# Will this change to a Trainium2 kernel pass its check?

The kernel runs 3 model parts in a row (beit, qwen317, starcoder3) on the 8 cores of one Trainium2 chip. It is written with Tile and Bass and kept as a source tree under src/, which a build step joins into one file. The check builds it, runs it in the instruction-level simulator with the race detector on, and compares the outputs with a reference. The source before the change passes.

## The change

~~~diff
--- a/src/beit/attn.py
+++ b/src/beit/attn.py
@@ -9,7 +9,7 @@
     return (s["a_pa"], (u + 1) // 4) if u % 4 == 3 else (s["a_pd"], u + 1 - (u + 1) // 4)
 def pe(k):
     nc, s, p, pT, v = k.nc.tensor, k.sem, k.sb("b_p"), k.sb("b_pT"), k.sb("b_v")
-    clock.spin(k, 3, 6)
+    clock.spin(k, 3, 3)
     nc.wait_ge(s["l_z"], 2)
     nc.wait_ge(s["l_qe"], 3 * TILES)
     nc.wait_ge(s["l_ve"], TILES)
--- a/src/beit/ln1.py
+++ b/src/beit/ln1.py
@@ -1,13 +1,13 @@
 from src.beit import fold, load
 from src.beit.config import FT, TILES
-from src.common import clock, consts, stream
+from src.common import clock, stream
 from src.common.counts import ROOT_LN1, STAT_LN1
 from src.common.kit import ACT, ADD, MUL, SUB
 SEMS = ("l_z", "l_st", "l_hn", "l_tr", "l_ev", "l_qk", "l_v", "l_qe", "l_ve")
 def dve(k):
     nc, s = k.nc.vector, k.sem
     x, bn, mv = k.sb("b_x"), k.sb("b_bn"), k.sb("b_mv")
-    for i in range(TILES + 4):
+    for i in range(TILES + 3):
         if i < TILES:
             stream.landed(k, nc, load.X[i])
             for c in range(2):
@@ -19,15 +19,12 @@
             normalize(k, 0)
         if 2 <= i <= TILES:
             normalize(k, i - 1)
+        if i == 2:
+            fold.bias_dve(k)
         if i == 3:
-            fold.bias_dve(k)
-        if i == 4:
             fold.value_dve(k)
-        if i == TILES + 3:
-            consts.vecs_dve(k, 1)
-            consts.vecs_dve(k, 2)
-        if i >= 4:
-            n = i - 4
+        if i >= 3:
+            n = i - 3
             nc.wait_ge(s["l_v"], n + 1)
             if n == 0:
                 nc.wait_ge(s["w_d"], 5)
@@ -48,12 +45,12 @@
         if i < TILES:
             nc.wait_ge(s["stat"], STAT_LN1 + i + 1)
             nc.activation(k.sb("b_rs")[:, i : i + 1], k.sb("b_mv")[:, i, 1:2], ACT.Sqrt, bias=k.sb("eps6")[:]).then_inc(s["root"], 1)
+        if i != 1 and i <= TILES:
+            n = max(i - 1, 0)
+            nc.wait_ge(s["l_tr"], n + 1)
+            nc.activation(hT[:, :, n * 128 : (n + 1) * 128], k.bank_bf(n % 2).rearrange("p (j t) -> p j t", j=FT), ACT.Copy).then_inc(s["l_ev"], 1)
         if i == 0:
             fold.scale_act(k)
-        if 2 <= i <= TILES + 1:
-            n = i - 2
-            nc.wait_ge(s["l_tr"], n + 1)
-            nc.activation(hT[:, :, n * 128 : (n + 1) * 128], k.bank_bf(n % 2).rearrange("p (j t) -> p j t", j=FT), ACT.Copy).then_inc(s["l_ev"], 1)
         if i >= 3:
             n = i - 3
             ps, at = k.bank(4 + n % 2), slice(n * 128, (n + 1) * 128)
@@ -77,13 +74,8 @@
         if i == 0:
             fold.bias_pe(k)
             clock.spin(k, 2, 4)
-        if i == 3:
+        if i == 2:
             fold.value_pe(k)
-        if i == TILES:
-            nc.wait_ge(s["w_d"], 5)
-            consts.pe(k, 1)
-            consts.pe(k, 2)
-            clock.spin(k, 3, 4)
         if i >= 1:
             n = i - 1
             if n == 0:
--- a/src/beit/load.py
+++ b/src/beit/load.py
@@ -2,15 +2,20 @@
 from src.beit.config import ORDER, SLOT, TILES
 from src.common.consts import VECS, column
 from src.common.kit import ADD, MUL
-WQKV, BV, SMALL, TOEP, WO, WUP, WDOWN, END = 1, 8, 9, 16, 17, 19, 20, 21
-X = (0, 4, 5, 6, 7)
+WQKV, BV, TOEP, WO, WUP, SMALL, WDOWN, END = 2, 8, 9, 10, 12, 13, 20, 21
+X = (0, 1, 5, 6, 7)
 SEMS = ("b_pre", "b_ga")
 def first_loads(k):
     x, wq = k.ins["beit_x"], k.sb("b_wqkv")
     tiles = [(k.sb("b_x")[:, i, :], x[i * 128 : (i + 1) * 128, :], None) for i in range(TILES)]
     weights = [(wq[:, n, :, :], by_eight(k.ins[f"beit_w_{name}"][:, :]), None) for n, name in enumerate(("q", "k", "v"))]
-    out = tiles[:1] + weights + tiles[1:]
+    out = tiles[:2] + weights + tiles[2:]
     out.append((k.sb("b_bv")[:], k.ins["beit_b_v"][:].partition_broadcast(128), None))
+    bias = k.ins["beit_pos_bias"]
+    out.append((k.sb("b_toep")[:], bass.AP(bias[:, :].tensor, 0, [[1, 128], [1279, 2], [1, 1152]]), None))
+    wo = rows(k, "beit_w_o")
+    out += [(k.sb("b_wo")[:, j : j + 4, :], wo[:, j : j + 4, :], None) for j in (0, 4)]
+    out.append((k.sb("b_wup")[:], rows(k, "beit_w_up"), None))
     assert len(out) == SMALL
     return out
 def loads(k, pid):
@@ -19,11 +24,6 @@
     for i in ORDER:
         a = SLOT[i]
         out.append((k.sb("b_xown")[a * 16 : (a + 1) * 16, :], x[bass.ds(pid * 16 + i * 128, 16), :], None))
-    bias = k.ins["beit_pos_bias"]
-    out.append((k.sb("b_toep")[:], bass.AP(bias[:, :].tensor, 0, [[1, 128], [1279, 2], [1, 1152]]), None))
-    wo = rows(k, "beit_w_o")
-    out += [(k.sb("b_wo")[:, j : j + 4, :], wo[:, j : j + 4, :], None) for j in (0, 4)]
-    out.append((k.sb("b_wup")[:], rows(k, "beit_w_up"), None))
     out.append((k.sb("b_wdown")[:], rows(k, "beit_w_down"), (("l_qe", 3 * TILES), ("l_ve", TILES))))
     assert len(out) == END - SMALL
     return out
--- a/src/common/counts.py
+++ b/src/common/counts.py
@@ -1,4 +1,4 @@
-SEMS = ("root", "flip", "stat", "sent", "first_sent", "end1", "end2", "end3", "end4", "end5")
+SEMS = ("root", "flip", "stat", "sent", "first_sent", "end2", "end3", "end4", "end5")
 ROOT_LN1, ROOT_LN2, ROOT_QIN, ROOT_QK, ROOT_QMLP, ROOT_STAR = 0, 5, 6, 8, 10, 12
 STAT_LN1, STAT_LN2, STAT_QMLP, STAT_STAR = 0, 5, 6, 8
 
--- a/src/main.py
+++ b/src/main.py
@@ -48,21 +48,20 @@
         k.y0_all = nc.dram_tensor("y0_all", [640, 1024], BF)
         k.y1_all = nc.dram_tensor("y1_all", [256, 2048], BF)
         k.sem = sems.take(tc, LOCAL, REMOTE)
-        used = [n for n in plan.tensors if n not in (*second.FIRST_USED, *third.FIRST_USED, *fourth.FIRST_USED)]
-        end1, end2, end3, end4, end5 = (k.sem[f"end{n}"] for n in (1, 2, 3, 4, 5))
-        with tc.tile_critical(name="attention", done={(end1, 1): k.memory(used)}):
+        used = [n for n in plan.tensors if n not in (*third.FIRST_USED, *fourth.FIRST_USED)]
+        end2, end3, end4, end5 = (k.sem[f"end{n}"] for n in (2, 3, 4, 5))
+        with tc.tile_critical(name="layers", done={(end2, 1): k.memory(used), (end2, 2): [k.y0_all[:, :], k.y1_all[:, :]]}):
             first.sp(k)
+            second.sp(k)
             first.pe(k)
+            second.pe(k)
             first.act(k)
+            second.act(k)
             first.dve(k)
+            second.dve(k)
             first.pool(k)
+            second.pool(k)
         rank = nc.partition_id([mybir.EngineType.SP, mybir.EngineType.Activation])
-        with tc.tile_critical(name="hidden", done={(end2, 1): k.memory(second.USED), (end2, 2): [k.y0_all[:, :], k.y1_all[:, :]]}):
-            second.sp(k)
-            second.pe(k)
-            second.act(k)
-            second.dve(k)
-            second.pool(k)
         with tc.If(rank == 0):
             nc.sync.dma_start(out=outs[0][:, :], in_=k.y0_all[:, :], max_dma_last_dim=1024)
             nc.sync.dma_start(out=outs[1][:, :], in_=k.y1_all[:, :], max_dma_last_dim=1024)
--- a/src/qwen/load.py
+++ b/src/qwen/load.py
@@ -1,23 +1,23 @@
 from src.beit.load import END as BEIT_END, rows
 from src.common.kit import MUL
 WQ = BEIT_END
-WGU = WQ + 1
+WKV = WQ + 1
+WGU = WKV + 2
 WO = WGU + 4
-WKV = WO + 1
-WGU2 = WKV + 2
+WGU2 = WO + 1
 WDOWN = WGU2 + 2
 END = WDOWN + 6
 GATE_UP = (WGU, WGU + 1, WGU + 2, WGU + 3, WGU2, WGU2 + 1)
-SEMS = ("q_small_in",)
+SEMS = ("q_small_in", "q_gain")
 def loads(k):
     mixed, normed, handed, joined = (("a_in", 80),), (("h_in1", 16),), (("y_in1", 16), ("ss_in1", 16)), (("h2_in0", 16),)
     def projection(name, lo, n, credits):
         return k.sb("q_wqkv")[:, :, lo : lo + n], rows(k, f"qwen317_w_{name}"), credits
     def gate_up(c, n, credits):
         return k.sb("q_wgu")[:, c, :, n * 256 : (n + 1) * 256], rows(k, f"qwen317_w_{('gate', 'up')[n]}")[:, :, c * 256 : (c + 1) * 256], credits
-    out = [projection("q", 0, 256, None), gate_up(0, 0, None), gate_up(0, 1, None), gate_up(1, 0, mixed), gate_up(1, 1, mixed),
-           (k.sb("q_wo")[:], rows(k, "qwen317_w_o"), normed), projection("k", 256, 128, normed), projection("v", 384, 128, normed),
-           gate_up(2, 0, handed), gate_up(2, 1, handed)]
+    out = [projection("q", 0, 256, None), projection("k", 256, 128, None), projection("v", 384, 128, None), gate_up(0, 0, None),
+           gate_up(0, 1, mixed), gate_up(1, 0, mixed), gate_up(1, 1, mixed), (k.sb("q_wo")[:], rows(k, "qwen317_w_o"), mixed),
+           gate_up(2, 0, normed), gate_up(2, 1, normed)]
     down = rows(k, "qwen317_w_down")
     out += [(k.sb("q_wdown")[:, m, :], down[:, m, :], handed if m < 3 else joined) for m in range(6)]
     assert len(out) == END - WQ
@@ -27,11 +27,17 @@
     for n, name in enumerate(("cos", "sin")):
         k.nc.sync.dma_start(out=k.sb("q_cs")[:, :, n, :], in_=k.ins[f"qwen317_{name}"][:, :].rearrange("(a p) c -> p a c", p=128)).then_inc(s, 16)
     for n, name in enumerate(("qn", "kn")):
-        k.nc.sync.dma_start(out=k.sb("q_gn")[:, n, :], in_=k.ins[f"qwen317_g_{name}"][:].partition_broadcast(128)).then_inc(s, 16)
+        k.nc.sync.dma_start(out=k.sb("q_gnrow")[0:1, n * 128 : (n + 1) * 128], in_=k.ins[f"qwen317_g_{name}"][:].unsqueeze(0)).then_inc(s, 16)
+def gains_pe(k):
+    k.nc.tensor.wait_ge(k.sem["q_small_in"], 64)
+    k.nc.tensor.matmul(k.bank(1)[:, 0:256], k.sb("ones")[0:1, :], k.sb("q_gnrow")[0:1, :], start=True, stop=True).then_inc(k.sem["q_gain"], 1)
+def gains_dve(k):
+    k.nc.vector.wait_ge(k.sem["q_gain"], 1)
+    k.nc.vector.tensor_copy(k.sb("q_gn")[:].rearrange("p n c -> p (n c)"), k.bank(1)[:, 0:256]).then_inc(k.sem["q_gain"], 1)
 def tables_pool(k):
     nc, cs, gn, tab = k.nc.gpsimd, k.sb("q_cs"), k.sb("q_gn"), k.sb("q_tab")
     nc.wait_ge(k.sem["o_d"], 13)
-    nc.wait_ge(k.sem["q_small_in"], 64)
+    nc.wait_ge(k.sem["q_gain"], 2)
     for t in range(4):
         half = slice(0, 64) if t in (0, 3) else slice(64, 128)
         for n, heads in enumerate((slice(0, 2), slice(2, 3))):
--- a/src/qwen/plan.py
+++ b/src/qwen/plan.py
@@ -13,6 +13,7 @@
     assert end <= ACTS + 40_960
     attn3, end = stack(ACTS + 45_568, ("b_hg", (128, 2, 256), BF), ("q_mixT", (128, 2, 2, 128), BF))
     attn4, end = stack(ACTS + 49_152, ("q_tab", (128, 2, 4, 3, 64), F32))
+    gains, _ = stack(ACTS + 56_064, ("q_gnrow", (1, 256), BF))
     recv, end = stack(W1 + 35_328, ("q_recv_o", (128, 2, 2048), BF))
     assert end == W2
     recv2, _ = stack(W2, ("q_recv", (128, 2, 2048), BF))
@@ -25,5 +26,5 @@
                       *mlp.ROWS, ("r_sq", (128, 2, 256), F32), ("r_g", (128, 2, 384), F32), ("r_tok", (128, 2, 64), F32), ("r_rs", (128, 2, 16), F32),
                       ("s_mom", (128, 2, 48), F32), ("s_h", (128, 2, 384), BF))
     assert end <= ACTS + 58_880, end - ACTS
-    return weights + early + attn + attn2 + attn3 + attn4 + recv + recv2 + wide + turned + inputs + tok + part + acts
+    return weights + early + attn + attn2 + attn3 + attn4 + gains + recv + recv2 + wide + turned + inputs + tok + part + acts
 
--- a/src/sections/first.py
+++ b/src/sections/first.py
@@ -17,6 +17,9 @@
     clock.spin(k, 2, 3)
     b_ln1.pe(k)
     b_attn.pe(k)
+    consts.pe(k, 1)
+    consts.pe(k, 2)
+    q_load.gains_pe(k)
     b_oproj.pe(k)
     b_mlp.up_pe(k)
     for a in range(5):
@@ -77,9 +80,12 @@
     consts.dve(k)
     b_ln1.zeros_dve(k)
     b_ln1.dve(k)
+    b_attn.dve(k)
+    consts.vecs_dve(k, 1)
+    consts.vecs_dve(k, 2)
     consts.dve_late(k)
     b_load.small_dve(k)
-    b_attn.dve(k)
+    q_load.gains_dve(k)
     b_oproj.dve(k)
     for a in range(5):
         b_mlp.down_dve(k, a)
@@ -111,8 +117,8 @@
 def pool(k):
     consts.pool(k)
     b_fold.scale_pool(k)
+    b_attn.pool(k)
     b_oproj.residual_pool(k)
-    b_attn.pool(k)
     b_oproj.pool(k)
     q_load.tables_pool(k)
     for a in range(5):
@@ -130,10 +136,7 @@
     stream.issue(k, b_load.first_loads(k), 0)
     consts.loads(k, k.nc.sync, 1)
     consts.loads(k, k.nc.sync, 2)
+    q_load.small_sp(k)
     stream.issue(k, b_load.loads(k, k.nc.sync.partition_id()), b_load.SMALL)
-    q_load.small_sp(k)
     stream.issue(k, q_load.loads(k), b_load.END, b_load.END)
-    for name, count in (("x_o", 8), ("t_a", 9), ("x_d", 3), ("x_ed", 4), ("x_ea", 4), ("h2_in0", 16)):
-        k.nc.sync.wait_ge(k.sem[name], count)
-    k.nc.sync.nop().then_inc(k.sem["end1"], 1)
 
--- a/src/sections/second.py
+++ b/src/sections/second.py
@@ -6,9 +6,6 @@
 from src.star import mlp as s_mlp
 from src.star import norm as s_norm
 Q, S = q_mlp.M, s_mlp.M
-FIRST_USED = ("q_hx0", "q_hx1", "m_tok", "s_hx0", "s_hx1", "s_bup", "q_recv", "q_y1T", "q_y1", "m_hid", "m_silu", "s_mom", "s_t", "s_h", "s_h_all", "s_wup", "s_wdown", "s_bd", "s_res", "s_part", "s_recv", "s_xa", "s_xb", "s_xr")
-USED = (*FIRST_USED, "b_y0", "ident", "pick", "ones", "ones32", "twos32", "eps5", "eps6", "warm", "vecs2", "b_y0T", "q_recv_o", "q_h2T", "q_h2_all", "q_wgu", "q_wdown", "q_part", "q_x1T",
-        "r_sq", "r_g", "r_tok", "r_rs")
 def pe(k):
     q_mlp.up_pe(k, 0, lambda: q_oproj.sum_pe(k, 1))
     q_oproj.square_pe(k, 1)
~~~

## Review

The diff moves engine calls in first.py, merges the two critical sections and adds a gains matmul to bank 1. What order do the engines follow in src/sections/first.py, and what now stands around consts.pe, gains_pe and the b_attn calls?

~~~text
$ cat -n src/sections/first.py | sed -n '10,89p'
10	from src.qwen import load as q_load
11	from src.qwen import oproj as q_oproj
12	from src.qwen import qkv as q_qkv
13	def pe(k):
14	    k.nc.tensor.wait_ge(k.sem["c_pool"], 4)
15	    clock.spin(k, 3, 6)
16	    consts.pe(k, 0)
17	    clock.spin(k, 2, 3)
18	    b_ln1.pe(k)
19	    b_attn.pe(k)
20	    b_oproj.pe(k)
21	    b_mlp.up_pe(k)
22	    for a in range(5):
23	        b_mlp.down_pe(k, a)
24	        if a in (2, 3):
25	            b_tail.reduce_pe(k, a - 2)
26	        if a in (3, 4):
27	            b_tail.square_pe(k, a - 3)
28	    q_qkv.pe(k, 0, 0, 16)
29	    for a in (2, 3, 4):
30	        b_tail.reduce_pe(k, a)
31	    q_qkv.pe(k, 1, 0, 8)
32	    q_attn.turn_pe(k, 0)
33	    q_qkv.pe(k, 1, 8, 12)
34	    q_attn.scores_pe(k, 0)
35	    q_qkv.pe(k, 1, 12, 16)
36	    q_attn.weights_pe(k, 0)
37	    q_attn.mix_pe(k, 0)
38	    q_oproj.pe(k, 0, 0, 2)
39	    q_attn.turn_pe(k, 1)
40	    q_oproj.pe(k, 0, 2, 4)
41	    q_attn.scores_pe(k, 1)
42	    q_attn.weights_pe(k, 1)
43	    q_attn.mix_pe(k, 1)
44	    q_oproj.sum_pe(k, 0)
45	    q_oproj.pe(k, 1, 0, 2)
46	    q_oproj.square_pe(k, 0)
47	    q_oproj.pe(k, 1, 2, 4)
48	    for a in range(5):
49	        b_tail.rows_pe(k, a)
50	def act(k):
51	    b_load.gains(k, k.nc.scalar)
52	    consts.loads(k, k.nc.scalar, 0)
53	    b_ln1.act(k)
54	    b_attn.act(k)
55	    b_oproj.act(k)
56	    b_mlp.up_act(k)
57	    for a in range(5):
58	        b_mlp.down_act(k, a)
59	        if a in (2, 3):
60	            b_tail.square_act(k, a - 2)
61	        if a in (3, 4):
62	            b_tail.square_out(k, a - 3)
63	    k.warm("Sqrt", 5)
64	    q_qkv.root_act(k, 0)
65	    q_qkv.root_act(k, 1)
66	    q_qkv.empty_act(k, 0)
67	    q_attn.soft_act(k, 0)
68	    q_qkv.empty_act(k, 1)
69	    q_oproj.empty_act(k, 0)
70	    q_attn.soft_act(k, 1)
71	    k.warm("Sqrt", 2)
72	    q_oproj.rows_act(k, 0)
73	    q_oproj.empty_act(k, 1)
74	    for a in range(5):
75	        b_tail.rows_act(k, a)
76	def dve(k):
77	    consts.dve(k)
78	    b_ln1.zeros_dve(k)
79	    b_ln1.dve(k)
80	    consts.dve_late(k)
81	    b_load.small_dve(k)
82	    b_attn.dve(k)
83	    b_oproj.dve(k)
84	    for a in range(5):
85	        b_mlp.down_dve(k, a)
86	        if a in (2, 3):
87	            b_tail.reduce_dve(k, a - 2)
88	            b_tail.gain_dve(k, a - 2)
89	    q_qkv.order_dve(k, 0)
~~~

The lines show PE running b_attn.pe then b_oproj.pe, and DVE running b_attn.dve then b_oproj.dve; the diff inserts the constants and gains between them. Which banks does each file name, and where would the gains matmul in bank 1 meet other writers or readers?

~~~text
$ grep -rnE 'bank(_bf)?\(' src/beit
src/beit/tail.py:18:        mm = nc.matmul(bank(k, a)[:, j * 16 : (j + 1) * 16], k.sb("b_recv")[:, a, j * 128 : (j + 1) * 128], k.sb("pick")[:, 0:16], start=True, stop=True)
src/beit/tail.py:20:def bank(k, a):
src/beit/tail.py:21:    return k.bank((0, 1, 6, 7, 5)[a])
src/beit/tail.py:28:    nc.tensor_tensor(tmp, bank(k, a)[:, 0:128].rearrange("p (j q) -> p j q", q=16), scale, MUL).then_inc(s["t_d"], 1)
src/beit/tail.py:40:        mm = nc.matmul(k.bank(4 + a)[0:16, 0:1], k.sb("b_ysq")[:, a, j * 16 : (j + 1) * 16], k.sb("ones")[:, 0:1], start=j == 0, stop=j == FT - 1)
src/beit/tail.py:45:    nc.activation(k.sb("q_ss")[:, a : a + 1], k.bank(4 + a)[0:16, 0:1], ACT.Copy).then_inc(s["t_a"], 1)
src/beit/tail.py:65:    nc.transpose(k.bank_bf(a % 2)[:, 0:128], k.sb("b_y0T")[:, a, :], k.sb("ident")[:]).then_inc(s["t_p"], 1)
src/beit/tail.py:69:    nc.activation(k.sb("b_y0")[:, a, :], k.bank_bf(a % 2)[:, 0:128], ACT.Copy).then_inc(s["t_a"], 1)
src/beit/mlp.py:24:                    mm = nc.matmul(k.bank(2 * m + n)[:, 0 : (a1 - a0) * 128], k.sb("b_wup")[:, j, m * 128 : (m + 1) * 128], rhs, start=j == 0, stop=j == FT - 1)
src/beit/mlp.py:32:            nc.activation(k.sb("b_hidT")[:, m, a0 * 128 : a1 * 128], k.bank(2 * m + n)[:, 0 : (a1 - a0) * 128], ACT.Gelu_apprx_tanh,
src/beit/mlp.py:45:            mm = nc.matmul(k.bank(PAIR[a] + n), k.sb("b_hidT")[:, m, a * 128 : (a + 1) * 128], k.sb("b_wdown")[:, m, n * 512 : (n + 1) * 512], start=m == 0, stop=m == MT - 1)
src/beit/mlp.py:52:    nc.tensor_copy(k.sb("b_part")[:, a, 0:512], k.bank(PAIR[a])).then_inc(s["d_ed"], 1)
src/beit/mlp.py:58:    nc.activation(k.sb("b_part")[:, a, 512:1024], k.bank(PAIR[a] + 1), ACT.Copy).then_inc(s["d_ea"], 1)
src/beit/attn.py:24:            tr = nc.transpose(k.bank_bf(6)[:, c * 128 : (c + 1) * 128], p[:, u % DEPTH, c * 128 : (c + 1) * 128], k.sb("ident")[:])
src/beit/attn.py:33:            mm = nc.matmul(k.bank(7)[:, 0:64], pT[:, u % 2, c * 128 : (c + 1) * 128], v[:, c, head : head + 64], start=c == 0, stop=c == TILES - 1)
src/beit/attn.py:43:    return k.bank(2 * (u % DEPTH), 2)
src/beit/attn.py:58:                nc.tensor_copy(k.sb("b_pT")[:, u % 2, :], k.bank_bf(6)[:, 0:640]).then_inc(s["a_pd"], 1)
src/beit/attn.py:72:            nc.activation(k.sb("b_pT")[:, 1, :], k.bank_bf(6)[:, 0:640], ACT.Copy).then_inc(s["a_pa"], 1)
src/beit/attn.py:77:            nc.activation(k.sb("b_mix")[:, n // 2, n % 2 * 64 : n % 2 * 64 + 64], k.bank(7)[:, 0:64], ACT.Copy,
src/beit/fold.py:30:            mm = nc.matmul(k.bank(3)[:, n : n + 1], w[:, n, j, :], b[:, j : j + 1], start=j == 0, stop=j == FT - 1)
src/beit/fold.py:33:        mm = nc.matmul(k.bank(3)[0:1, 128:256], b[:, j : j + 1], w[:, 2, j, :], start=j == 0, stop=j == FT - 1)
src/beit/fold.py:38:    nc.matmul(k.bank(2)[:, 0:128], k.sb("b_one")[0:1, :], k.sb("b_vrow")[0:1, :], start=True, stop=True).then_inc(s["w_b"], 1)
src/beit/fold.py:49:    nc.tensor_scalar(k.sb("b_q8")[:], k.bank(3)[:, 0:1], column(k, "beit_b_q", 0), 0.125, ADD, MUL).then_inc(s["w_d"], 1)
src/beit/fold.py:50:    nc.tensor_scalar(k.sb("b_kb")[:], k.bank(3)[:, 1:2], column(k, "beit_b_k", 0), 0.0, ADD, ADD).then_inc(s["w_d"], 1)
src/beit/fold.py:51:    nc.tensor_copy(k.sb("b_vrow")[0:1, :], k.bank(3)[0:1, 128:256]).then_inc(s["w_d"], 1)
src/beit/fold.py:56:    nc.tensor_tensor(k.sb("b_bvb")[:], k.bank(2)[:, 0:128], k.sb("b_bv")[:], ADD).then_inc(s["w_d"], 1)
src/beit/ln1.py:34:            nc.tensor_tensor(k.sb("b_v")[:, n, :], k.bank(6 + n % 2)[:, 0:128], k.sb("b_bvb")[:], ADD).then_inc(s["l_ve"], 1)
src/beit/ln1.py:56:            nc.activation(hT[:, :, n * 128 : (n + 1) * 128], k.bank_bf(n % 2).rearrange("p (j t) -> p j t", j=FT), ACT.Copy).then_inc(s["l_ev"], 1)
src/beit/ln1.py:59:            ps, at = k.bank(4 + n % 2), slice(n * 128, (n + 1) * 128)
src/beit/ln1.py:75:                t = nc.transpose(k.bank_bf(i % 2)[:, j * 128 : (j + 1) * 128], h[:, i, j::FT], k.sb("ident")[:])
src/beit/ln1.py:100:                    out = k.bank(6 + n % 2)[:, 0:128] if m == 2 else k.bank(4 + n % 2)[:, m * 128 : (m + 1) * 128]
src/beit/oproj.py:17:    turn(nc, (k.bank_bf(0), k.bank_bf(1)), mixo, ident, s["o_p"])
src/beit/oproj.py:26:    turn(nc, (k.bank_bf(4), k.bank_bf(5)), h2, ident, s["o_p"], ((s["o_d"], 15), (s["o_a"], 2)))
src/beit/oproj.py:29:        t = nc.transpose(k.bank(6 + j // HALF)[:, j % HALF * OWN : (j % HALF + 1) * OWN], k.sb("b_x1")[:, j * 128 : (j + 1) * 128], k.sb("ident32")[0:OWN, 0:OWN])
src/beit/oproj.py:33:    return k.bank(n)[0:OWN, 0:QUARTER]
src/beit/oproj.py:53:    nc.tensor_copy(k.sb("b_mixT")[:, 0:HALF, :], k.bank_bf(0)[:, 0 : HALF * OWN].rearrange("p (j t) -> p j t", t=OWN)).then_inc(s["o_d"], 1)
src/beit/oproj.py:72:        nc.tensor_scalar(k.sb("b_h2T")[:, j, :], k.bank_bf(4)[:, j * OWN : (j + 1) * OWN], column(k, "beit_g_m", j), column(k, "beit_b_m", j), MUL, ADD).then_inc(s["o_d"], 1)
src/beit/oproj.py:75:        src = k.bank(6 + h)[:, 0 : HALF * OWN].rearrange("p (j a q) -> p a j q", j=HALF, q=16)
src/beit/oproj.py:83:    nc.activation(k.sb("b_mixT")[:, HALF:FT, :], k.bank_bf(1)[:, 0 : HALF * OWN].rearrange("p (j t) -> p j t", t=OWN), ACT.Copy).then_inc(s["o_a"], 1)
src/beit/oproj.py:90:        nc.activation(k.sb("b_h2T")[:, HALF + j, :], k.bank_bf(5)[:, j * OWN : (j + 1) * OWN], ACT.Identity,
~~~

The first listing of PE and DVE order does not show the constants themselves. In src/common/consts.py, which banks, semaphores and tiles do pe, vecs_dve and dve_late, which the diff moves past attention, and column use?

~~~text
$ cat -n src/common/consts.py | sed -n '1,80p'
1	from concourse import mybir
2	from src.common.kit import ADD, BF, F32, FREE
3	PACKS = (
4	    (("beit_b_q", 1), ("beit_b_k", 1)),
5	    (("beit_g_m", 8), ("beit_b_m", 8), ("beit_b_up", 4), ("beit_b_down", 8), ("beit_ls_m", 8)),
6	    (("qwen317_g_a", 16), ("qwen317_g_m", 16), ("starcoder3_g_m", 24), ("starcoder3_b_m", 24), ("starcoder3_b_up", 6)),
7	)
8	WIDTH = tuple(sum(n for _, n in pack) for pack in PACKS)
9	SEMS = ("c_pool", "c_d", "c_v0", "c_v1", "c_v2", "c_p")
10	VECS = (7, 8, 9)
11	PLACE = ((3, 600), (2, 0), (2, 64))
12	MASKED = -1e30
13	def rows():
14	    return [("ident", (128, 128), BF), ("flip", (128, 128), BF), ("pick", (128, 16), BF), ("spread", (128, 240), BF), ("ident32", (128, 128), F32), ("ones", (128, 128), BF),
15	            *((f"vecs{p}", (128, w), F32) for p, w in enumerate(WIDTH)),
16	            ("mask", (128, 128), BF), ("warm", (128, 8), F32), ("ones32", (128, 1), F32), ("twos32", (128, 1), F32), ("eps6", (128, 1), F32), ("eps5", (128, 1), F32)]
17	def column(k, name, j, n=1):
18	    for p, pack in enumerate(PACKS):
19	        at = 0
20	        for other, count in pack:
21	            if other == name:
22	                return k.sb(f"vecs{p}")[:, at + j : at + j + n]
23	            at += count
24	    raise KeyError(name)
25	def loads(k, engine, p):
26	    at = 0
27	    for name, n in PACKS[p]:
28	        src = k.ins[name][:].rearrange("(j f) -> j f", f=128)
29	        engine.dma_start(out=k.sb(f"vec_rows{p}")[at : at + n, :], in_=src).then_inc(k.sem[f"c_v{p}"], 16)
30	        at += n
31	def pool(k):
32	    nc, s = k.nc.gpsimd, k.sem["c_pool"]
33	    for name in ("ident", "flip", "mask"):
34	        nc.memset(k.sb(name)[:], 0.0).then_inc(s, 1)
35	    differ, least = mybir.AluOpType.not_equal, mybir.AluOpType.is_ge
36	    for n, (name, step, base, op, fill) in enumerate((("ident", -1, 0, differ, 1.0), ("flip", 1, -127, differ, 1.0), ("mask", -1, 0, least, MASKED))):
37	        t = k.sb(name)[:]
38	        nc.wait_ge(s, n + 1)
39	        nc.affine_select(out=t, in_=t, pattern=[[step, 128]], compare_op=op, fill=fill, base=base, channel_multiplier=1).then_inc(s, 1)
40	def dve(k):
41	    nc, s = k.nc.vector, k.sem
42	    for name, value in (("eps6", 1e-6), ("eps5", 1e-5), ("ones", 1.0), ("ones32", 1.0), ("twos32", 2.0), ("spread", 0.0)):
43	        nc.memset(k.sb(name)[:], value).then_inc(s["c_d"], 1)
44	def turned(k, p):
45	    return k.bank_bf(PLACE[p][0])[:, PLACE[p][1] : PLACE[p][1] + WIDTH[p]]
46	def vecs_dve(k, p):
47	    k.nc.vector.wait_ge(k.sem["c_p"], 3 if p else 1)
48	    k.nc.vector.tensor_copy(k.sb(f"vecs{p}")[:], turned(k, p)).then_inc(k.sem["c_d"], 1)
49	def dve_late(k):
50	    nc, s, ident = k.nc.vector, k.sem, k.sb("ident")
51	    nc.wait_ge(s["c_pool"], 4)
52	    nc.tensor_copy(k.sb("ident32")[:], ident[:]).then_inc(s["c_d"], 1)
53	    with k.nc.allow_low_precision("sums of zeros and one 1 are exact"):
54	        nc.tensor_reduce(k.sb("pick")[:], ident[:].rearrange("p (r q) -> p q r", q=16), axis=FREE, op=ADD).then_inc(s["c_d"], 1)
55	    nc.wait_ge(s["c_d"], 11)
56	    nc.tensor_copy(k.sb("spread")[:, 112:128], k.sb("pick")[:]).then_inc(s["c_d"], 1)
57	def pe(k, p):
58	    nc, s, n = k.nc.tensor, k.sem, WIDTH[p]
59	    nc.wait_ge(s["c_pool"], 4)
60	    nc.wait_ge(s[f"c_v{p}"], 16 * len(PACKS[p]))
61	    nc.transpose(turned(k, p), k.sb(f"vec_rows{p}")[0:n, :], k.sb("ident")[0:n, 0:n]).then_inc(s["c_p"], 1)
~~~

The constants turn into bank 2 (PLACE, consts.py line 11) and bank 1 is also written at oproj.py line 17 and by attention through bank(2 * (u % DEPTH), 2). Hazards: bank 2 or 1 overwritten while attention reads; bank 1 overwritten before gains_dve reads. What do PE, DVE and ACT wait for in oproj.py?

~~~text
$ cat -n src/beit/oproj.py | sed -n '1,80p'
1	from src.beit import load
2	from src.beit.config import FT, OWN, TILES
3	from src.common import clock, exchange, stream
4	from src.common.consts import column
5	from src.common.counts import ROOT_LN2, STAT_LN2
6	from src.common.kit import ACT, ADD, MUL, SUB
7	SEMS = ("o_p", "o_d", "o_a", "o_xb", "h_sent")
8	RESIDUAL = 19
9	QUARTERS, QUARTER = 4, 256
10	REMOTE = ("h_in0", "h_in1")
11	HALF = FT // 2
12	PIECE = 4
13	def pe(k):
14	    nc, s, ident, mixo, h2 = k.nc.tensor, k.sem, k.sb("ident"), k.sb("b_mixo"), k.sb("b_h2")
15	    clock.spin(k, 5, 10)
16	    nc.wait_ge(s["a_in"], exchange.LANDED * TILES)
17	    turn(nc, (k.bank_bf(0), k.bank_bf(1)), mixo, ident, s["o_p"])
18	    nc.wait_ge(s["o_d"], 1)
19	    nc.wait_ge(s["o_a"], 1)
20	    for n in range(QUARTERS):
21	        for j in range(FT):
22	            if n == 0 and j % HALF == 0:
23	                stream.landed(k, nc, load.WO + j // HALF)
24	            mm = nc.matmul(quarter(k, n), k.sb("b_mixT")[:, j, :], k.sb("b_wo")[:, j, n * QUARTER : (n + 1) * QUARTER], start=j == 0, stop=j == FT - 1)
25	        mm.then_inc(s["o_p"], 1)
26	    turn(nc, (k.bank_bf(4), k.bank_bf(5)), h2, ident, s["o_p"], ((s["o_d"], 15), (s["o_a"], 2)))
27	    nc.wait_ge(s["o_d"], 12)
28	    for j in range(FT):
29	        t = nc.transpose(k.bank(6 + j // HALF)[:, j % HALF * OWN : (j % HALF + 1) * OWN], k.sb("b_x1")[:, j * 128 : (j + 1) * 128], k.sb("ident32")[0:OWN, 0:OWN])
30	        if j % HALF == HALF - 1:
31	            t.then_inc(s["o_p"], 1)
32	def quarter(k, n):
33	    return k.bank(n)[0:OWN, 0:QUARTER]
34	def residual_pool(k):
35	    nc, s, xb = k.nc.gpsimd, k.sem["o_xb"], k.sb("b_xb")
36	    nc.wait_ge(k.sem["l_ve"], TILES)
37	    for n in range(7):
38	        stream.landed(k, nc, load.SMALL + n)
39	    nc.tensor_tensor(xb[:], k.sb("b_bo")[:], k.sb("b_lsa")[:], MUL).then_inc(s, 1)
40	    nc.wait_ge(s, 1)
41	    nc.tensor_tensor(xb[:], xb[:], k.sb("b_xown")[:], ADD).then_inc(s, 1)
42	def turn(nc, banks, src, ident, done, ready=None):
43	    for j in range(FT):
44	        if ready and j % HALF == 0:
45	            nc.wait_ge(*ready[j // HALF])
46	        t = nc.transpose(banks[j // HALF][:, j % HALF * OWN : (j % HALF + 1) * OWN], src[:, j * 128 : (j + 1) * 128], ident[0:OWN, 0:OWN])
47	        if j % HALF == HALF - 1:
48	            t.then_inc(done, 1)
49	def dve(k):
50	    nc, s, x1, xb = k.nc.vector, k.sem, k.sb("b_x1"), k.sb("b_xb")
51	    bn, mv, rs = k.sb("b_bn")[0:OWN], k.sb("b_mv")[0:OWN], k.sb("b_rs")[0:OWN]
52	    nc.wait_ge(s["o_p"], 1)
53	    nc.tensor_copy(k.sb("b_mixT")[:, 0:HALF, :], k.bank_bf(0)[:, 0 : HALF * OWN].rearrange("p (j t) -> p j t", t=OWN)).then_inc(s["o_d"], 1)
54	    nc.wait_ge(s["o_xb"], 2)
55	    for n in range(QUARTERS):
56	        at = slice(n * QUARTER, (n + 1) * QUARTER)
57	        nc.wait_ge(s["o_p"], 3 + n)
58	        nc.tensor_tensor(x1[:, at], quarter(k, n), k.sb("b_lsa")[:, at], MUL).then_inc(s["o_d"], 1)
59	        nc.wait_ge(s["o_d"], 3 * n + 2)
60	        nc.tensor_tensor(x1[:, at], x1[:, at], xb[:, at], ADD).then_inc(s["o_d"], 1)
61	        nc.wait_ge(s["o_d"], 3 * n + 3)
62	        nc.bn_stats(out=bn[:, n // 2, n % 2, :], in_=x1[:, at]).then_inc(s["o_d"], 1)
63	    nc.wait_ge(s["o_d"], 13)
64	    nc.bn_aggr(out=mv[:, 0, :], in_=bn[:, 0:2, :, :].rearrange("p a b c -> p (a b) c")).then_inc(s["stat"], 1)
65	    nc.wait_ge(s["root"], ROOT_LN2 + 1)
66	    nc.reciprocal(rs[:, 0:1], rs[:, 0:1]).then_inc(s["flip"], 1)
67	    nc.wait_ge(s["flip"], ROOT_LN2 + 1)
68	    nc.scalar_tensor_tensor(rs[:, 1:2], mv[:, 0, 0:1], -1.0, rs[:, 0:1], MUL, MUL).then_inc(s["o_d"], 1)
69	    nc.tensor_scalar(k.sb("b_h2")[:, 0:512], x1[:, 0:512], mv[:, 0, 0:1], rs[:, 0:1], SUB, MUL).then_inc(s["o_d"], 1)
70	    nc.wait_ge(s["o_p"], 7)
71	    for j in range(HALF):
72	        nc.tensor_scalar(k.sb("b_h2T")[:, j, :], k.bank_bf(4)[:, j * OWN : (j + 1) * OWN], column(k, "beit_g_m", j), column(k, "beit_b_m", j), MUL, ADD).then_inc(s["o_d"], 1)
73	    for h in range(2):
74	        nc.wait_ge(s["o_p"], 9 + h)
75	        src = k.bank(6 + h)[:, 0 : HALF * OWN].rearrange("p (j a q) -> p a j q", j=HALF, q=16)
76	        out = k.sb("b_xbT")[:, :, h * HALF : (h + 1) * HALF, :]
77	        for a in range(TILES):
78	            bias = k.sb("b_bdl")[:, h * HALF : (h + 1) * HALF].unsqueeze(2).to_broadcast([128, HALF, 16])
79	            nc.tensor_tensor(out[:, a, :, :], src[:, a, :, :], bias, ADD).then_inc(s["o_d"], 1)
80	def act(k):
~~~

The grep on banks shows attention holding pairs of banks from 2 * (u % DEPTH) at attn.py line 43. How deep is DEPTH, and what does the last PE instruction of attention wait for, so that banks 1 and 2 are free when consts.pe and gains_pe follow?

~~~text
$ cat -n src/beit/attn.py | sed -n '1,80p'
1	from src.beit import load
2	from src.beit.config import ORDER, TILES
3	from src.common import clock, exchange, stream
4	from src.common.kit import ACT, FREE, MAX
5	UNITS, DEPTH = 2 * TILES, 3
6	SEMS = ("a_s", "a_max", "a_exp", "a_rec", "a_pt", "a_pd", "a_pa", "a_av", "a_mix", "a_sent")
7	REMOTE = ("a_in",)
8	def emptied(s, u):
9	    return (s["a_pa"], (u + 1) // 4) if u % 4 == 3 else (s["a_pd"], u + 1 - (u + 1) // 4)
10	def pe(k):
11	    nc, s, p, pT, v = k.nc.tensor, k.sem, k.sb("b_p"), k.sb("b_pT"), k.sb("b_v")
12	    clock.spin(k, 3, 6)
13	    nc.wait_ge(s["l_z"], 2)
14	    nc.wait_ge(s["l_qe"], 3 * TILES)
15	    nc.wait_ge(s["l_ve"], TILES)
16	    stream.landed(k, nc, load.TOEP)
17	    for u in range(DEPTH):
18	        scores(k, u)
19	    for u in range(UNITS):
20	        nc.wait_ge(s["a_exp"], u + 1)
21	        if u:
22	            nc.wait_ge(*emptied(s, u - 1))
23	        for c in range(TILES):
24	            tr = nc.transpose(k.bank_bf(6)[:, c * 128 : (c + 1) * 128], p[:, u % DEPTH, c * 128 : (c + 1) * 128], k.sb("ident")[:])
25	        tr.then_inc(s["a_pt"], 1)
26	        if u + DEPTH < UNITS:
27	            scores(k, u + DEPTH)
28	        nc.wait_ge(*emptied(s, u))
29	        if u:
30	            nc.wait_ge(s["a_mix"], u)
31	        head = u % 2 * 64
32	        for c in range(TILES):
33	            mm = nc.matmul(k.bank(7)[:, 0:64], pT[:, u % 2, c * 128 : (c + 1) * 128], v[:, c, head : head + 64], start=c == 0, stop=c == TILES - 1)
34	        mm.then_inc(s["a_av"], 1)
35	def scores(k, u):
36	    nc, i, head = k.nc.tensor, ORDER[u // 2], u % 2
37	    ps, u0 = banks(k, u), 512 - 128 * i
38	    for lo, hi in ((0, 512), (512, 640)):
39	        nc.matmul(ps[:, lo:hi], k.sb("flip")[:], k.sb("b_toep")[:, head, u0 + lo : u0 + hi], start=True, stop=False)
40	        mm = nc.matmul(ps[:, lo:hi], k.sb("b_qT")[:, head, i * 128 : (i + 1) * 128], k.sb("b_kT")[:, lo:hi], start=False, stop=True)
41	    mm.then_inc(k.sem["a_s"], 1)
42	def banks(k, u):
43	    return k.bank(2 * (u % DEPTH), 2)
44	def dve(k):
45	    nc, s = k.nc.vector, k.sem
46	    for u in range(-2, UNITS):
47	        if u + 2 < UNITS:
48	            n = u + 2
49	            nc.wait_ge(s["a_s"], n + 1)
50	            nc.tensor_reduce(k.sb("b_nmax")[:, n : n + 1], banks(k, n)[:, 0:640], axis=FREE, op=MAX, negate=True).then_inc(s["a_max"], 1)
51	        if u >= 0:
52	            nc.wait_ge(s["a_exp"], u + 1)
53	            nc.reciprocal(k.sb("b_rec")[:, u : u + 1], k.sb("b_sum")[:, u : u + 1]).then_inc(s["a_rec"], 1)
54	            if u % 4 != 3:
55	                nc.wait_ge(s["a_pt"], u + 1)
56	                if u >= 2:
57	                    nc.wait_ge(s["a_av"], u - 1)
58	                nc.tensor_copy(k.sb("b_pT")[:, u % 2, :], k.bank_bf(6)[:, 0:640]).then_inc(s["a_pd"], 1)
59	def act(k):
60	    nc, s = k.nc.scalar, k.sem
61	    for u in range(UNITS + 2):
62	        if u < UNITS:
63	            nc.wait_ge(s["a_max"], u + 1)
64	            if u >= DEPTH:
65	                nc.wait_ge(s["a_pt"], u - DEPTH + 1)
66	            nc.activation(k.sb("b_p")[:, u % DEPTH, :], banks(k, u)[:, 0:640], ACT.Exp, bias=k.sb("b_nmax")[:, u : u + 1],
67	                          accum_out=k.sb("b_sum")[:, u : u + 1]).then_inc(s["a_exp"], 1)
68	        if 1 <= u <= UNITS and u % 4 == 0:
69	            n = u - 1
70	            nc.wait_ge(s["a_pt"], n + 1)
71	            nc.wait_ge(s["a_av"], n - 1)
72	            nc.activation(k.sb("b_pT")[:, 1, :], k.bank_bf(6)[:, 0:640], ACT.Copy).then_inc(s["a_pa"], 1)
73	        if u >= 2:
74	            n = u - 2
75	            nc.wait_ge(s["a_av"], n + 1)
76	            nc.wait_ge(s["a_rec"], n + 1)
77	            nc.activation(k.sb("b_mix")[:, n // 2, n % 2 * 64 : n % 2 * 64 + 64], k.bank(7)[:, 0:64], ACT.Copy,
78	                          scale=k.sb("b_rec")[:, n : n + 1]).then_inc(s["a_mix"], 1)
79	def pool(k):
80	    for a in range(TILES):
~~~

attn.py lines 20 and 66 close banks 0 to 5 after attention: PE has waited a_exp 10, past every reduce and exponent read. Bank 1 remains: oproj.py line 16 waits a_in, then line 17 overwrites it with no o_d wait. Does Pool's send in attn.py depend on DVE work after attention?

~~~text
$ cat -n src/beit/attn.py | sed -n '79,100p'
79	def pool(k):
80	    for a in range(TILES):
81	        k.nc.gpsimd.wait_ge(k.sem["a_mix"], 2 * a + 2)
82	        exchange.scatter(k, k.sb("b_mixo")[a * 16 : (a + 1) * 16, :], k.sb("b_mix")[:, a, :], "R (S q) f -> S q (R f)", "a_in", "a_sent")
~~~

The bank grep named tail.py lines 65 and 69 as writer and reader of bank_bf(a % 2), the last PE and ACT work of first.py. With end1 gone, which waits still order tail's bank readers against whatever second.py starts?

~~~text
$ cat -n src/beit/tail.py | sed -n '32,85p'
32	    nc, s = k.nc.scalar, k.sem
33	    nc.wait_ge(s["t_d"], 2 * a + 2)
34	    nc.activation(k.sb("b_ysq")[:, a, :], k.sb("b_y0T")[:, a, :], ACT.Square).then_inc(s["t_a"], 1)
35	def square_pe(k, a):
36	    nc, s = k.nc.tensor, k.sem
37	    nc.wait_ge(s["t_a"], a + 1)
38	    nc.wait_ge(s["d_ea" if a else "d_ed"], 3)
39	    for j in range(FT):
40	        mm = nc.matmul(k.bank(4 + a)[0:16, 0:1], k.sb("b_ysq")[:, a, j * 16 : (j + 1) * 16], k.sb("ones")[:, 0:1], start=j == 0, stop=j == FT - 1)
41	    mm.then_inc(s["t_p"], 1)
42	def square_out(k, a):
43	    nc, s = k.nc.scalar, k.sem
44	    nc.wait_ge(s["t_p"], a + 3)
45	    nc.activation(k.sb("q_ss")[:, a : a + 1], k.bank(4 + a)[0:16, 0:1], ACT.Copy).then_inc(s["t_a"], 1)
46	def gain_dve(k, a):
47	    nc, s = k.nc.vector, k.sem
48	    nc.wait_ge(s["t_d"], 2 * a + 2)
49	    out = k.sb("b_hg")[:, a, :].rearrange("p (n c) -> p n c", n=2)
50	    for n in range(2):
51	        op = nc.tensor_tensor(rows.tiles(out[:, n, :]), rows.tiles(k.sb("b_y0T")[:, a, :]), rows.each_token(column(k, "qwen317_g_a", 8 * n, 8), 8), MUL)
52	    op.then_inc(s["t_g"], 1)
53	def early_pool(k, a):
54	    k.nc.gpsimd.wait_ge(k.sem["t_g"], a + 1)
55	    exchange.spread(k, k.sb("q_h_all")[:, a, :, :], k.sb("b_hg")[:, a, :], "R p t -> S p R t", f"y_in{a}", "y_sent")
56	def square_pool(k, a):
57	    k.nc.gpsimd.wait_ge(k.sem["t_a"], a + 3)
58	    exchange.spread(k, k.sb("q_ss_all")[:, a : a + 1], k.sb("q_ss")[:, a : a + 1], "R q c -> S (R q) c", f"ss_in{a}", "y_sent")
59	def rows_pe(k, a):
60	    nc, s = k.nc.tensor, k.sem
61	    nc.wait_ge(s["t_d"], 2 * a + 2)
62	    nc.wait_ge(s["q_un"], 2)
63	    if a >= 2:
64	        nc.wait_ge(s["t_a"], a + 3)
65	    nc.transpose(k.bank_bf(a % 2)[:, 0:128], k.sb("b_y0T")[:, a, :], k.sb("ident")[:]).then_inc(s["t_p"], 1)
66	def rows_act(k, a):
67	    nc, s = k.nc.scalar, k.sem
68	    nc.wait_ge(s["t_p"], a + 8)
69	    nc.activation(k.sb("b_y0")[:, a, :], k.bank_bf(a % 2)[:, 0:128], ACT.Copy).then_inc(s["t_a"], 1)
70	def rows_pool(k):
71	    def place(a):
72	        tile = k.y0_all[ORDER[a] * 128 : ORDER[a] * 128 + 128, :]
73	        return lambda rank: tile[16 * rank : 16 * rank + 16, :].rearrange("q (j f) -> j q f", j=FT)
74	    k.nc.gpsimd.wait_ge(k.sem["t_a"], 9)
75	    exchange.to_first(k, [(place(a), k.sb("b_y0")[:, a, :]) for a in range(TILES)], "y0_in")
~~~

Besides the banks of tail.py, the diff lets second.pe start with q_mlp.up_pe directly after rows_pe. Which banks does the qwen folder write, and which of them could meet tail's banks 0 and 1 after the merge?

~~~text
$ grep -rnE 'bank(_bf|s)?\(|def up_pe|def spin|up_pe|Q_SUM|wait_ge' src/qwen/mlp.py
10:def up_pe(k, u, halfway=None):
16:        nc.wait_ge(s["m_h"], u - 1)
21:        mm = nc.matmul(k.bank(u % 2), k.sb(f"q_hx{a}")[:, j, :], k.sb("q_wgu")[:, c, j, :], start=j == 0, stop=j == FT - 1)
25:    nc.wait_ge(s["m_u"], u + 1)
27:        nc.wait_ge(s["m_h"], u - 1)
28:    nc.activation(k.sb("m_silu")[:, u % 2, :], k.bank(u % 2)[:, 0:CHUNK], ACT.Silu).then_inc(s["m_s"], 1)
31:    nc.wait_ge(s["m_s"], u + 1)
33:        nc.wait_ge(s["m_t"], u - 1)
34:    nc.tensor_tensor(k.sb("m_tok")[:, u % 2, :], k.bank(u % 2)[:, CHUNK : 2 * CHUNK], k.sb("m_silu")[:, u % 2, :], MUL).then_inc(s["m_h"], 1)
~~~

Pool's send waits a_mix alone (attn.py line 81), so nothing there names gains_dve. In tail.py rows_pe leaves ACT reads of banks 0 and 1, and mlp.py line 21 writes bank(u % 2). Which waits stand ahead of that write, with nothing now between rows_pe and up_pe?

~~~text
$ cat -n src/qwen/mlp.py | sed -n '1,36p'
1	from src.common import stream
2	from src.common.kit import ACT, MUL
3	from src.common.mlp import CHUNK, CHUNKS, ordered
4	from src.qwen import load
5	from src.qwen.config import FT
6	class M:
7	    arrived, gathered, input, tiles, order = "h2_in", "q_h2_all", "q_hx", FT, 0
8	    down, down_load, part, recv = "q_wdown", load.WDOWN, "q_part", "q_recv"
9	    unit, half, first, chunks, sent = 0, 0, 0, 4, 32
10	def up_pe(k, u, halfway=None):
11	    nc, s, a, c = k.nc.tensor, k.sem, u // CHUNKS, u % CHUNKS
12	    if a == 0:
13	        stream.landed(k, nc, load.GATE_UP[2 * c])
14	        stream.landed(k, nc, load.GATE_UP[2 * c + 1])
15	    if u >= 2:
16	        nc.wait_ge(s["m_h"], u - 1)
17	    for j in range(FT):
18	        ordered(k, M, a, j)
19	        if halfway and j == FT // 2:
20	            halfway()
21	        mm = nc.matmul(k.bank(u % 2), k.sb(f"q_hx{a}")[:, j, :], k.sb("q_wgu")[:, c, j, :], start=j == 0, stop=j == FT - 1)
22	    mm.then_inc(s["m_u"], 1)
23	def up_act(k, u):
24	    nc, s = k.nc.scalar, k.sem
25	    nc.wait_ge(s["m_u"], u + 1)
26	    if u >= 2:
27	        nc.wait_ge(s["m_h"], u - 1)
28	    nc.activation(k.sb("m_silu")[:, u % 2, :], k.bank(u % 2)[:, 0:CHUNK], ACT.Silu).then_inc(s["m_s"], 1)
29	def up_dve(k, u):
30	    nc, s = k.nc.vector, k.sem
31	    nc.wait_ge(s["m_s"], u + 1)
32	    if u >= 2:
33	        nc.wait_ge(s["m_t"], u - 1)
34	    nc.tensor_tensor(k.sb("m_tok")[:, u % 2, :], k.bank(u % 2)[:, CHUNK : 2 * CHUNK], k.sb("m_silu")[:, u % 2, :], MUL).then_inc(s["m_h"], 1)
~~~

attn.py line 82 sends through exchange.scatter, and lines 15 of oproj.py and 12 of attn.py call clock.spin. Which waits, semaphores and memory do exchange and clock in src/common use, and does any of them tie a_in to DVE after attention?

~~~text
$ grep -rnE 'def |wait_ge|then_inc|matmul|LANDED|bank\(' src/common
src/common/clock.py:1:def spin(k, bank, count):
src/common/clock.py:4:        k.nc.tensor.matmul(k.bank(bank), ident, ident.unsqueeze(1).to_broadcast([128, 4, 128]), start=True, stop=True)
src/common/kit.py:10:    def __init__(self, tc, ins, outs, arena):
src/common/kit.py:13:    def sb(self, name):
src/common/kit.py:15:    def memory(self, names):
src/common/kit.py:17:    def bank(self, b, n=1):
src/common/kit.py:19:    def bank_bf(self, b, n=1):
src/common/kit.py:20:        return self.bank(b, n).bitcast(BF)
src/common/kit.py:21:    def warm(self, name, n):
src/common/arena.py:4:def nbytes(shape, dtype):
src/common/arena.py:10:    def __init__(self, nc, slab, base, psum):
src/common/arena.py:12:    def place(self, plan):
src/common/arena.py:17:def stack(offset, *rows):
src/common/arena.py:23:def psum_tensor(nc):
src/common/stream.py:3:def names():
src/common/stream.py:5:def issue(k, loads, first, first_short=1 << 30):
src/common/stream.py:9:            sp.wait_ge(k.sem[f"ring{n % RING}"], 16 * (n // RING))
src/common/stream.py:12:            sp.wait_ge(k.sem[name], count)
src/common/stream.py:13:        sp.dma_start(out=out, in_=src, max_dma_last_dim=RUN if long else None).then_inc(k.sem[f"ring{n % RING}"], 16)
src/common/stream.py:14:def landed(k, engine, n):
src/common/stream.py:15:    engine.wait_ge(k.sem[f"ring{n % RING}"], 16 * (n // RING + 1))
src/common/mlp.py:8:def order_dve(k, M, a):
src/common/mlp.py:10:    nc.wait_ge(s[f"{M.arrived}{a}"], exchange.LANDED)
src/common/mlp.py:12:        nc.wait_ge(s["p_sent"], M.sent)
src/common/mlp.py:16:        nc.tensor_copy(out, src).then_inc(s["m_o"], 1)
src/common/mlp.py:17:def ordered(k, M, a, j):
src/common/mlp.py:19:        k.nc.tensor.wait_ge(k.sem["m_o"], M.order + M.tiles // 4 * a + j // 4 + 1)
src/common/mlp.py:20:def turn_pe(k, M, u):
src/common/mlp.py:22:    nc.wait_ge(s["m_h"], n + 1)
src/common/mlp.py:23:    nc.wait_ge(s["m_e"], n)
src/common/mlp.py:25:        nc.wait_ge(s["m_ed"], (M.first + M.chunks * a) // 2)
src/common/mlp.py:28:    t.then_inc(s["m_t"], 1)
src/common/mlp.py:29:def turn_dve(k, M, u):
src/common/mlp.py:31:    nc.wait_ge(s["m_t"], n + 1)
src/common/mlp.py:33:        nc.wait_ge(s["m_d"], M.before * (a + 1))
src/common/mlp.py:34:    nc.tensor_copy(k.sb("m_hid")[:, a, 2 * c : 2 * c + 2, :], k.bank_bf(4)[:, 0:CHUNK].rearrange("p (m t) -> p m t", m=2)).then_inc(s["m_e"], 1)
src/common/mlp.py:35:def down_pe(k, M, a, last_turn):
src/common/mlp.py:40:            nc.wait_ge(s["m_ea" if c % 2 else "m_ed"], (n - 4) // 2 + 1)
src/common/mlp.py:42:            nc.wait_ge(s["m_ed"], n // 2)
src/common/mlp.py:43:            nc.wait_ge(s["m_ea"], n // 2)
(96 lines in all)
~~~

The merged section also lets second.py's tiles start beside first.py's, and mlp.py names q_hx tiles. Who increments or waits on h2_in, y0_in, t_a, q_un, q_gain and q_small_in, so that their order against tail and mlp is known?

~~~text
$ grep -rnE 'h2_in|y0_in|"t_a"|"q_un"|"q_small_in"|"end[1-5]"|h2_sent|q_hx' src
src/qwen/mlp.py:7:    arrived, gathered, input, tiles, order = "h2_in", "q_h2_all", "q_hx", FT, 0
src/qwen/mlp.py:21:        mm = nc.matmul(k.bank(u % 2), k.sb(f"q_hx{a}")[:, j, :], k.sb("q_wgu")[:, c, j, :], start=j == 0, stop=j == FT - 1)
src/qwen/plan.py:9:    attn, end = stack(ACTS + 20_480, ("q_un", (128, 2, 512), F32), ("q_rope", (128, 4, 3, 64), F32), ("q_qk", (128, 2, 3, 128), BF), ("q_qkT", (128, 2, 3, 128), BF))
src/qwen/plan.py:21:    inputs, _ = stack(ACTS + 28_672, ("q_hx0", (128, 16, 128), BF), ("q_hx1", (128, 16, 128), BF))
src/qwen/load.py:11:SEMS = ("q_small_in",)
src/qwen/load.py:13:    mixed, normed, handed, joined = (("a_in", 80),), (("h_in1", 16),), (("y_in1", 16), ("ss_in1", 16)), (("h2_in0", 16),)
src/qwen/load.py:26:    s = k.sem["q_small_in"]
src/qwen/load.py:34:    nc.wait_ge(k.sem["q_small_in"], 64)
src/qwen/qkv.py:6:SEMS = ("q_gd", "q_qkv", "q_un", "q_v", "q_sq", "q_rot")
src/qwen/qkv.py:42:    nc.activation(k.sb("q_un")[:, a, :], k.bank(a), ACT.Copy, scale=small[:, RS + a : RS + a + 1]).then_inc(s["q_un"], 1)
src/qwen/qkv.py:43:    nc.wait_ge(s["q_un"], a + 1)
src/qwen/qkv.py:45:        nc.activation(k.sb("q_junk")[:, h, :], k.sb("q_un")[:, a, h * DH : (h + 1) * DH], ACT.Square,
src/qwen/qkv.py:52:    nc.wait_ge(s["q_un"], a + 1)
src/qwen/qkv.py:53:    nc.tensor_copy(k.sb("q_v")[:, a, :], k.sb("q_un")[:, a, 3 * DH : 4 * DH]).then_inc(s["q_v"], 1)
src/qwen/qkv.py:57:    nc.wait_ge(s["q_un"], a + 1)
src/qwen/qkv.py:59:    u = k.sb("q_un")[:, a, 0 : 3 * DH].rearrange("p (h two c) -> p two h c", two=2, c=DH // 2)
src/qwen/oproj.py:8:REMOTE = ("o_in0", "o_in1", "h2_in0", "h2_in1")
src/qwen/oproj.py:72:    exchange.spread(k, k.sb("q_h2_all")[:, a, :, :], k.sb("q_h2T")[:, a, :], "R p c -> S p R c", f"h2_in{a}", "sent")
src/sections/third.py:27:    k.nc.gpsimd.nop().then_inc(k.sem["end5"], 1)
src/sections/third.py:30:    k.nc.sync.nop().then_inc(k.sem["end3"], 1)
src/sections/first.py:136:    for name, count in (("x_o", 8), ("t_a", 9), ("x_d", 3), ("x_ed", 4), ("x_ea", 4), ("h2_in0", 16)):
src/sections/first.py:138:    k.nc.sync.nop().then_inc(k.sem["end1"], 1)
src/sections/fourth.py:14:    sp.nop().then_inc(k.sem["end4"], 1)
src/sections/second.py:9:FIRST_USED = ("q_hx0", "q_hx1", "m_tok", "s_hx0", "s_hx1", "s_bup", "q_recv", "q_y1T", "q_y1", "m_hid", "m_silu", "s_mom", "s_t", "s_h", "s_h_all", "s_wup", "s_wdown", "s_bd", "s_res", "s_part", "s_recv", "s_xa", "s_xb", "s_xr")
src/sections/second.py:109:    sp.nop().then_inc(k.sem["end2"], 1)
src/sections/second.py:110:    exchange.first_waits(k, sp, {"y0_in": 5, "y1_in": 2})
src/sections/second.py:111:    sp.nop().then_inc(k.sem["end2"], 1)
src/common/counts.py:1:SEMS = ("root", "flip", "stat", "sent", "first_sent", "end1", "end2", "end3", "end4", "end5")
src/beit/tail.py:5:SEMS = ("t_p", "t_d", "t_a", "t_g", "y_sent")
src/beit/tail.py:7:REMOTE = ("y_in0", "y_in1", "ss_in0", "ss_in1", "y0_in")
src/beit/tail.py:16:        nc.wait_ge(s["t_a"], 4)
src/beit/tail.py:34:    nc.activation(k.sb("b_ysq")[:, a, :], k.sb("b_y0T")[:, a, :], ACT.Square).then_inc(s["t_a"], 1)
src/beit/tail.py:37:    nc.wait_ge(s["t_a"], a + 1)
src/beit/tail.py:45:    nc.activation(k.sb("q_ss")[:, a : a + 1], k.bank(4 + a)[0:16, 0:1], ACT.Copy).then_inc(s["t_a"], 1)
src/beit/tail.py:57:    k.nc.gpsimd.wait_ge(k.sem["t_a"], a + 3)
src/beit/tail.py:62:    nc.wait_ge(s["q_un"], 2)
src/beit/tail.py:64:        nc.wait_ge(s["t_a"], a + 3)
src/beit/tail.py:69:    nc.activation(k.sb("b_y0")[:, a, :], k.bank_bf(a % 2)[:, 0:128], ACT.Copy).then_inc(s["t_a"], 1)
src/beit/tail.py:74:    k.nc.gpsimd.wait_ge(k.sem["t_a"], 9)
src/beit/tail.py:75:    exchange.to_first(k, [(place(a), k.sb("b_y0")[:, a, :]) for a in range(TILES)], "y0_in")
(41 lines in all)
~~~

mlp.py shows no wait on t_a before u = 0 writes bank 0; the 40 printed lines of src/common left exchange and the y0_in question unshown, so that point stays open. Could the changed DVE, ACT and PE order in src/beit/ln1.py lock before either bank is reached?

~~~text
$ cat -n src/beit/ln1.py | sed -n '6,85p'
6	SEMS = ("l_z", "l_st", "l_hn", "l_tr", "l_ev", "l_qk", "l_v", "l_qe", "l_ve")
7	def dve(k):
8	    nc, s = k.nc.vector, k.sem
9	    x, bn, mv = k.sb("b_x"), k.sb("b_bn"), k.sb("b_mv")
10	    for i in range(TILES + 4):
11	        if i < TILES:
12	            stream.landed(k, nc, load.X[i])
13	            for c in range(2):
14	                nc.bn_stats(out=bn[:, i, c, :], in_=x[:, i, c * 512 : (c + 1) * 512]).then_inc(s["l_st"], 1)
15	            nc.wait_ge(s["l_st"], 2 * i + 2)
16	            nc.bn_aggr(out=mv[:, i, :], in_=bn[:, i, :, :]).then_inc(s["stat"], 1)
17	        if i == 0:
18	            fold.first_dve(k)
19	            normalize(k, 0)
20	        if 2 <= i <= TILES:
21	            normalize(k, i - 1)
22	        if i == 3:
23	            fold.bias_dve(k)
24	        if i == 4:
25	            fold.value_dve(k)
26	        if i == TILES + 3:
27	            consts.vecs_dve(k, 1)
28	            consts.vecs_dve(k, 2)
29	        if i >= 4:
30	            n = i - 4
31	            nc.wait_ge(s["l_v"], n + 1)
32	            if n == 0:
33	                nc.wait_ge(s["w_d"], 5)
34	            nc.tensor_tensor(k.sb("b_v")[:, n, :], k.bank(6 + n % 2)[:, 0:128], k.sb("b_bvb")[:], ADD).then_inc(s["l_ve"], 1)
35	def normalize(k, n):
36	    nc, s, rs = k.nc.vector, k.sem, k.sb("b_rs")[:, n : n + 1]
37	    nc.wait_ge(s["root"], ROOT_LN1 + n + 1)
38	    nc.reciprocal(rs, rs).then_inc(s["flip"], 1)
39	    nc.wait_ge(s["flip"], ROOT_LN1 + n + 1)
40	    nc.tensor_scalar(k.sb("b_h")[:, n, :], k.sb("b_x")[:, n, :], k.sb("b_mv")[:, n, 0:1], rs, SUB, MUL).then_inc(s["l_hn"], 1)
41	def zeros_dve(k):
42	    for head in range(2):
43	        other = slice(64 - head * 64, 128 - head * 64)
44	        k.nc.vector.memset(k.sb("b_qT")[other, head, :], 0.0).then_inc(k.sem["l_z"], 1)
45	def act(k):
46	    nc, s, hT = k.nc.scalar, k.sem, k.sb("b_hT")
47	    for i in range(TILES + 3):
48	        if i < TILES:
49	            nc.wait_ge(s["stat"], STAT_LN1 + i + 1)
50	            nc.activation(k.sb("b_rs")[:, i : i + 1], k.sb("b_mv")[:, i, 1:2], ACT.Sqrt, bias=k.sb("eps6")[:]).then_inc(s["root"], 1)
51	        if i == 0:
52	            fold.scale_act(k)
53	        if 2 <= i <= TILES + 1:
54	            n = i - 2
55	            nc.wait_ge(s["l_tr"], n + 1)
56	            nc.activation(hT[:, :, n * 128 : (n + 1) * 128], k.bank_bf(n % 2).rearrange("p (j t) -> p j t", j=FT), ACT.Copy).then_inc(s["l_ev"], 1)
57	        if i >= 3:
58	            n = i - 3
59	            ps, at = k.bank(4 + n % 2), slice(n * 128, (n + 1) * 128)
60	            nc.wait_ge(s["l_qk"], 2 * n + 2)
61	            if n == 0:
62	                nc.wait_ge(s["w_d"], 3)
63	            for head in range(2):
64	                own = slice(head * 64, head * 64 + 64)
65	                nc.activation(k.sb("b_qT")[own, head, at], ps[own, 0:128], ACT.Identity, bias=k.sb("b_q8")[own], scale=0.125).then_inc(s["l_qe"], 1)
66	            nc.activation(k.sb("b_kT")[:, at], ps[:, 128:256], ACT.Identity, bias=k.sb("b_kb")[:]).then_inc(s["l_qe"], 1)
67	def pe(k):
68	    nc, s, h, hT, w = k.nc.tensor, k.sem, k.sb("b_h"), k.sb("b_hT"), k.sb("b_wf")
69	    for i in range(TILES + 1):
70	        if i < TILES:
71	            nc.wait_ge(s["l_hn"], i + 1)
72	            if i >= 2:
73	                nc.wait_ge(s["l_ev"], i - 1)
74	            for j in range(FT):
75	                t = nc.transpose(k.bank_bf(i % 2)[:, j * 128 : (j + 1) * 128], h[:, i, j::FT], k.sb("ident")[:])
76	            t.then_inc(s["l_tr"], 1)
77	        if i == 0:
78	            fold.bias_pe(k)
79	            clock.spin(k, 2, 4)
80	        if i == 3:
81	            fold.value_pe(k)
82	        if i == TILES:
83	            nc.wait_ge(s["w_d"], 5)
84	            consts.pe(k, 1)
85	            consts.pe(k, 2)
~~~

ln1.py shows normalize(2) at DVE i = 3 ahead of the moved value_dve, and PE's i = 2 transposes ahead of value_pe, so this pair does not lock; fold.first_dve and exchange.scatter were not opened and stay open. Does the check report the unordered accesses to banks 1 and 0?

## Verdict

1. The change moves the constants after attention, adds a gains matmul in bank 1, merges both sections and drops end1.
2. Constants, bank 2: closed. Before them PE has waited a_exp 10 (attn.py 20), past the reads of banks 0 to 5; quarter 2 writes bank 2 after o_d 1 (oproj.py 18), which DVE raises after vecs_dve.
3. Gains, bank 1: fires. gains_dve reads 256 F32 columns, 1024 bytes. PE then waits a_in only (oproj.py 16) and turns four 80-token blocks into bank_bf(1), 640 bytes. a_in is sent after a_mix (attn.py 81); o_d 1 is awaited after the turn. Before, no gains matmul used the bank. exchange.scatter was not read.
4. Tail, bank 0: fires. rows_act(4) reads bank 0. end1 waited t_a 9 and separated the sections. Now PE goes from rows_pe to up_pe, which waits for weights, for m_o through ordered, and for m_h only from u = 2 (mlp.py 12-21); none of these names t_a.
5. LN1: value_pe stands after PE's i = 2 transposes, and value_dve after normalize(2), so this pair does not lock. fold.first_dve against the earlier eviction in ACT stays open, weighed as a small risk of deadlock.
6. Open: memory of second.py's tiles after the merge, and the SP load credits; either would likely also be a race.
7. Heaviest: steps 3 and 4, a data race.

Forecast: data race.

## The check

~~~text
tile_stack_beit_qwen317_starcoder3.py: 37 modules, 1739 lines
E   concourse.bass_interp.WorkerRaceCondition: Worker process crashed during simulation: 2 (exit code 1), 4 (exit code 1), 5 (exit code 1), 6 (exit code 1), 7 (exit code 1), 8 (exit code 1)
E   Worker 2 raised bass_rust.PsumBankConflict: PSUM bank conflict (core 1): PE WRITE(psum_all) and the earlier DVE READ(psum_all) both use PSUM bank 1, partitions 0-31, and nothing orders them: the earlier instruction is DVE instruction #81 and engine PE is only synchronized with DVE instructions through #73. Two engines may not access one 2048-byte PSUM bank within the same 32-partition quadrant at the same time, reads included and whether or not their bytes overlap (here partitions 0-127 on DVE and 0-127 on PE): the bank is one single-ported RAM per partition and the hardware does not arbitrate. On trn2 the NEFF runs to completion and NRT reports TRAINIUM_NC_ERROR_TYPE_PSUM_COLLISION (NRT_EXEC_COMPLETED_WITH_ERR, code 1004), a colliding read can return corrupted data and a colliding Activation or DVE write is mostly dropped; measured for every pairing of a PE write, an Activation read or write and a DVE read or write in one block, clean across quadrants and across banks. Order the two with a semaphore wait, or put them on different banks. (neuron-cc's scheduler fences such pairs, 
E   Prior Instruction I-2370 : DVE TensorCopy wait:S[q_gain]>=1 out=[dt.bfloat16@timed_kernel/q_gn_169_set:[[256, 128], [1, 256]]] in=[dt.float32@psum_all_set+512:[[4096, 128], [1, 256]]]  update:S[q_gain]++1 layer=timed_kernel
E   Current Instruction I-1080 :  PE Matmult out=[dt.bfloat16@psum_all_set+1024:[[8192, 128], [1, 80]]] in=[dt.bfloat16@timed_kernel/ident_95_set:[[128, 80], [1, 80]], dt.bfloat16@timed_kernel/b_mixo_144_set+512:[[1024, 80], [1, 128]]] start_tensor_calc=True stop_tensor_calc=True is_transpose=True tile_size=(128, 128) tile_position=(0, 0)  layer=timed_kernel
E   Prior READ AP: PhysicalAccessPattern(ap=[[4096, 128], [1, 256]], offset=512, dtype=dt.float32, dynamic_ap_info=None, memref='psum_all', memsetref='psum_all_set', shape_register=None, bass_ap=None)
E   Current WRITE AP: PhysicalAccessPattern(ap=[[8192, 128], [1, 80]], offset=1024, dtype=dt.bfloat16, dynamic_ap_info=None, memref='psum_all', memsetref='psum_all_set', shape_register=None, bass_ap=None)
E   Prior Instruction Traceback:
E     File "test_sim_stack_beit_qwen317_starcoder3.py", line 1161, in test_tile_stack_beit_qwen317_starcoder3
E       _rtest()
E     File "test_sim_stack_beit_qwen317_starcoder3.py", line 867, in test_tile_stack_beit_qwen317_starcoder3
E       _ret = tile_stack_beit_qwen317_starcoder3_kernel(tc, ins, outs)
E     File "src/main.py:60, in tile_stack_beit_qwen317_starcoder3_kernel
E       sections_first__dve(k)
E     File "src/sections/first.py:88, in sections_first__dve
E       qwen_load__gains_dve(k)
E     File "src/qwen/load.py:36, in qwen_load__gains_dve
E       k.nc.vector.tensor_copy(k.sb("q_gn")[:].rearrange("p n c -> p (n c)"), k.bank(1)[:, 0:256]).then_inc(k.sem["q_gain"], 1)
E   Current Instruction Traceback:
E     File "test_sim_stack_beit_qwen317_starcoder3.py", line 1161, in test_tile_stack_beit_qwen317_starcoder3
E       _rtest()
E     File "test_sim_stack_beit_qwen317_starcoder3.py", line 867, in test_tile_stack_beit_qwen317_starcoder3
E       _ret = tile_stack_beit_qwen317_starcoder3_kernel(tc, ins, outs)
E     File "src/main.py:56, in tile_stack_beit_qwen317_starcoder3_kernel
E       sections_first__pe(k)
E     File "src/sections/first.py:23, in sections_first__pe
E       beit_oproj__pe(k)
E     File "src/beit/oproj.py:17, in beit_oproj__pe
E       beit_oproj__turn(nc, (k.bank_bf(0), k.bank_bf(1)), mixo, ident, s["o_p"])
E     File "src/beit/oproj.py:46, in beit_oproj__turn
E       t = nc.transpose(banks[j // beit_oproj__HALF][:, j % beit_oproj__HALF * beit_config__OWN : (j % beit_oproj__HALF + 1) * beit_config__OWN], src[:, j * 128 : (j + 1) * 128], ident[0:beit_config__OWN, 0:beit_config__OWN])
E   (The other workers' errors are in this exception's `raised`, and on stderr.)
1 failed
~~~

## Finding the cause

The result shows the race of step 3: PE's turn at oproj.py line 46 overwrites bank 1 after gains_dve's read at load.py line 36, unordered. Do the other workers in check.log name this pair alone, or other instructions too?

~~~text
$ grep -rnE 'Worker [0-9] raised|File "src/(beit|qwen|star|common)|Current Instruction I|Prior Instruction I' check.log
330:E   Worker 2 raised bass_rust.PsumBankConflict: PSUM bank conflict (core 1): PE WRITE(psum_all) and the earlier DVE READ(psum_all) both use PSUM bank 1, partitions 0-31, and nothing orders them: the earlier instruction is DVE instruction #81 and engine PE is only synchronized with DVE instructions through #73. Two 
332:E   Prior Instruction I-2370 : DVE TensorCopy wait:S[q_gain]>=1 out=[dt.bfloat16@timed_kernel/q_gn_169_set:[[256, 128], [1, 256]]] in=[dt.float32@psum_all_set+512:[[4096, 128], [1, 256]]]  update:S[q_gain]++1 layer=timed_kernel
333:E   Current Instruction I-1080 :  PE Matmult out=[dt.bfloat16@psum_all_set+1024:[[8192, 128], [1, 80]]] in=[dt.bfloat16@timed_kernel/ident_95_set:[[128, 80], [1, 80]], dt.bfloat16@timed_kernel/b_mixo_144_set+512:[[1024, 80], [1, 128]]] start_tensor_calc=True stop_tensor_calc=True is_transpose=True tile_size=(128, 1
347:E     File "src/qwen/load.py:36, in qwen_load__gains_dve
360:E     File "src/beit/oproj.py:17, in beit_oproj__pe
362:E     File "src/beit/oproj.py:46, in beit_oproj__turn
~~~

The question on q_gain's order against a_in is answered by the run; the question on banks 0 and 1 after tail is not. In src/sections/second.py, what do PE, ACT, DVE and Pool start with once the end1 wait is gone?

~~~text
$ cat -n src/sections/second.py | sed -n '1,80p'
1	from src.beit import tail as b_tail
2	from src.common import exchange, mlp, stream
3	from src.qwen import mlp as q_mlp
4	from src.qwen import oproj as q_oproj
5	from src.star import load as s_load
6	from src.star import mlp as s_mlp
7	from src.star import norm as s_norm
8	Q, S = q_mlp.M, s_mlp.M
9	def pe(k):
10	    q_mlp.up_pe(k, 0, lambda: q_oproj.sum_pe(k, 1))
11	    q_oproj.square_pe(k, 1)
12	    q_mlp.up_pe(k, 1)
13	    mlp.turn_pe(k, Q, 0)
14	    q_mlp.up_pe(k, 2)
15	    mlp.turn_pe(k, Q, 1)
16	    mlp.down_pe(k, Q, 0, lambda: mlp.turn_pe(k, Q, 2))
17	    q_mlp.up_pe(k, 3)
18	    q_mlp.up_pe(k, 4)
19	    mlp.turn_pe(k, Q, 3)
20	    s_norm.sum_pe(k, 0)
21	    q_mlp.up_pe(k, 5, lambda: s_norm.total_pe(k, 0))
22	    mlp.turn_pe(k, Q, 4)
23	    mlp.down_pe(k, Q, 1, lambda: mlp.turn_pe(k, Q, 5))
24	    s_mlp.up_pe(k, 0)
25	    s_mlp.up_pe(k, 1)
26	    s_norm.rows_pe(k, 0)
27	    mlp.turn_pe(k, S, 0)
28	    s_mlp.up_pe(k, 2, lambda: s_norm.sum_pe(k, 1))
29	    mlp.turn_pe(k, S, 1)
30	    s_norm.total_pe(k, 1)
31	    mlp.down_pe(k, S, 0, lambda: mlp.turn_pe(k, S, 2))
32	    s_norm.rows_pe(k, 1)
33	def act(k):
34	    q_oproj.rows_act(k, 1)
35	    k.warm("Silu", 3)
36	    for u in (0, 1, 2):
37	        q_mlp.up_act(k, u)
38	    mlp.down_act(k, Q, 0)
39	    q_mlp.up_act(k, 3)
40	    q_mlp.up_act(k, 4)
41	    s_norm.out_act(k, 0)
42	    s_norm.root_act(k, 0)
43	    k.warm("Silu", 6)
44	    q_mlp.up_act(k, 5)
45	    mlp.down_act(k, Q, 1)
46	    s_norm.rows_act(k, 0)
47	    k.warm("Gelu_apprx_tanh", 4)
48	    for u in (0, 1):
49	        s_mlp.up_act(k, u)
50	    s_norm.out_act(k, 1)
51	    s_mlp.up_act(k, 2)
52	    s_norm.root_act(k, 1)
53	    k.warm("Gelu_apprx_tanh", 5)
54	    mlp.down_act(k, S, 0)
55	    s_norm.rows_act(k, 1)
56	def dve(k):
57	    mlp.order_dve(k, Q, 0)
58	    q_oproj.rows_dve(k, 1)
59	    q_oproj.norm_dve(k, 1)
60	    q_mlp.up_dve(k, 0)
61	    q_mlp.up_dve(k, 1)
62	    mlp.turn_dve(k, Q, 0)
63	    q_mlp.up_dve(k, 2)
64	    mlp.turn_dve(k, Q, 1)
65	    mlp.turn_dve(k, Q, 2)
66	    mlp.down_dve(k, Q, 0)
67	    mlp.order_dve(k, Q, 1)
68	    q_mlp.up_dve(k, 3)
69	    q_mlp.up_dve(k, 4)
70	    mlp.turn_dve(k, Q, 3)
71	    s_norm.out_dve(k, 0)
72	    s_norm.moments_dve(k, 0)
73	    s_norm.norm_dve(k, 0)
74	    q_mlp.up_dve(k, 5)
75	    mlp.turn_dve(k, Q, 4)
76	    mlp.turn_dve(k, Q, 5)
77	    mlp.down_dve(k, Q, 1)
78	    mlp.order_dve(k, S, 0)
79	    s_norm.order_dve(k, 0)
80	    mlp.turn_dve(k, S, 0)
~~~

The run shows a missing order for bank 1 at the first section's PE; the PE order puts rows_pe last there. What do DVE and Pool do at the end of src/sections/first.py after the merge, which line 89 onwards did not show before?

~~~text
$ cat -n src/sections/first.py | sed -n '76,142p'
76	    q_oproj.empty_act(k, 1)
77	    for a in range(5):
78	        b_tail.rows_act(k, a)
79	def dve(k):
80	    consts.dve(k)
81	    b_ln1.zeros_dve(k)
82	    b_ln1.dve(k)
83	    b_attn.dve(k)
84	    consts.vecs_dve(k, 1)
85	    consts.vecs_dve(k, 2)
86	    consts.dve_late(k)
87	    b_load.small_dve(k)
88	    q_load.gains_dve(k)
89	    b_oproj.dve(k)
90	    for a in range(5):
91	        b_mlp.down_dve(k, a)
92	        if a in (2, 3):
93	            b_tail.reduce_dve(k, a - 2)
94	            b_tail.gain_dve(k, a - 2)
95	    q_qkv.order_dve(k, 0)
96	    q_qkv.order_dve(k, 1)
97	    q_qkv.root_dve(k, 0)
98	    q_qkv.root_dve(k, 1)
99	    q_qkv.rotate_dve(k, 0)
100	    q_attn.turn_dve(k, 0)
101	    q_attn.soft_dve(k, 0)
102	    for a in (2, 3, 4):
103	        b_tail.reduce_dve(k, a)
104	    q_attn.norm_dve(k, 0)
105	    q_attn.weights_dve(k, 0)
106	    q_attn.mix_dve(k, 0)
107	    q_qkv.rotate_dve(k, 1)
108	    q_oproj.empty_dve(k, 0)
109	    q_attn.turn_dve(k, 1)
110	    q_attn.soft_dve(k, 1)
111	    q_attn.norm_dve(k, 1)
112	    q_attn.weights_dve(k, 1)
113	    q_attn.mix_dve(k, 1)
114	    q_oproj.rows_dve(k, 0)
115	    q_oproj.norm_dve(k, 0)
116	    q_oproj.empty_dve(k, 1)
117	def pool(k):
118	    consts.pool(k)
119	    b_fold.scale_pool(k)
120	    b_attn.pool(k)
121	    b_oproj.residual_pool(k)
122	    b_oproj.pool(k)
123	    q_load.tables_pool(k)
124	    for a in range(5):
125	        b_mlp.down_pool(k, a)
126	        if a in (2, 3):
127	            b_tail.early_pool(k, a - 2)
128	        if a in (3, 4):
129	            b_tail.square_pool(k, a - 3)
130	    q_qkv.value_pool(k, 0)
131	    q_qkv.value_pool(k, 1)
132	    q_oproj.empty_pool(k, 0)
133	    q_oproj.norm_pool(k, 0)
134	    q_oproj.empty_pool(k, 1)
135	def sp(k):
136	    stream.issue(k, b_load.first_loads(k), 0)
137	    consts.loads(k, k.nc.sync, 1)
138	    consts.loads(k, k.nc.sync, 2)
139	    q_load.small_sp(k)
140	    stream.issue(k, b_load.loads(k, k.nc.sync.partition_id()), b_load.SMALL)
141	    stream.issue(k, q_load.loads(k), b_load.END, b_load.END)
~~~

mlp.py's ordered waits m_o, and order_dve raises it from the landed rows. Which tiles does src/common/mlp.py write there, and does order_dve or its neighbours wait for anything ACT raises after tail's rows_act?

~~~text
$ cat -n src/common/mlp.py | sed -n '1,60p'
1	from src.common import exchange, stream
2	from src.common.kit import ACT, BF
3	CHUNKS, CHUNK = 3, 256
4	SEMS = ("m_o", "m_u", "m_s", "m_h", "m_t", "m_e", "m_d", "m_ed", "m_ea", "p_sent")
5	REMOTE = ("p_in0", "p_in1", "p_in2", "p_in3", "p_last")
6	ROWS = [("m_hid", (128, 2, 6, 128), BF), ("m_silu", (128, 2, CHUNK), BF)]
7	FIRST_BANK = 2
8	def order_dve(k, M, a):
9	    nc, s = k.nc.vector, k.sem
10	    nc.wait_ge(s[f"{M.arrived}{a}"], exchange.LANDED)
11	    if M.half and a:
12	        nc.wait_ge(s["p_sent"], M.sent)
13	    for g in range(M.tiles // 4):
14	        out = k.sb(f"{M.input}{a}")[:, 4 * g : 4 * g + 4, :].rearrange("p j (r q) -> p r j q", q=16)
15	        src = k.sb(M.gathered)[:, a, :, 64 * g : 64 * g + 64].rearrange("p r (j q) -> p r j q", q=16)
16	        nc.tensor_copy(out, src).then_inc(s["m_o"], 1)
17	def ordered(k, M, a, j):
18	    if j % 4 == 0:
19	        k.nc.tensor.wait_ge(k.sem["m_o"], M.order + M.tiles // 4 * a + j // 4 + 1)
20	def turn_pe(k, M, u):
21	    nc, s, n, a = k.nc.tensor, k.sem, M.unit + u, u // CHUNKS
22	    nc.wait_ge(s["m_h"], n + 1)
23	    nc.wait_ge(s["m_e"], n)
24	    if u % CHUNKS == 0:
25	        nc.wait_ge(s["m_ed"], (M.first + M.chunks * a) // 2)
26	    for m in range(2):
27	        t = nc.transpose(k.bank_bf(4)[:, m * 128 : (m + 1) * 128], k.sb("m_tok")[:, n % 2, m * 128 : (m + 1) * 128], k.sb("ident")[:])
28	    t.then_inc(s["m_t"], 1)
29	def turn_dve(k, M, u):
30	    nc, s, n, a, c = k.nc.vector, k.sem, M.unit + u, u // CHUNKS, u % CHUNKS
31	    nc.wait_ge(s["m_t"], n + 1)
32	    if c == 0 and M.half:
33	        nc.wait_ge(s["m_d"], M.before * (a + 1))
34	    nc.tensor_copy(k.sb("m_hid")[:, a, 2 * c : 2 * c + 2, :], k.bank_bf(4)[:, 0:CHUNK].rearrange("p (m t) -> p m t", m=2)).then_inc(s["m_e"], 1)
35	def down_pe(k, M, a, last_turn):
36	    nc, s = k.nc.tensor, k.sem
37	    for c in range(M.chunks):
38	        n = M.first + M.chunks * a + c
39	        if c >= 4:
40	            nc.wait_ge(s["m_ea" if c % 2 else "m_ed"], (n - 4) // 2 + 1)
41	        elif c == 0 and n:
42	            nc.wait_ge(s["m_ed"], n // 2)
43	            nc.wait_ge(s["m_ea"], n // 2)
44	        for m in range(6):
45	            if c == 0 and a == 0:
46	                stream.landed(k, nc, M.down_load + m)
47	            if c == 0 and m == 0:
48	                nc.wait_ge(s["m_e"], M.unit + CHUNKS * a + 2)
49	            if c == 0 and m == 4:
50	                last_turn()
51	                nc.wait_ge(s["m_e"], M.unit + CHUNKS * (a + 1))
52	            bank = FIRST_BANK if c == 0 else 4 + c % 4
53	            mm = nc.matmul(k.bank(bank), k.sb("m_hid")[:, a, m, :], k.sb(M.down)[:, m, c * 512 : (c + 1) * 512], start=m == 0, stop=m == 5)
54	        mm.then_inc(s["m_d"], 1)
55	def down_dve(k, M, a):
56	    empty(k, k.nc.vector, M, a, 0)
57	def down_act(k, M, a):
58	    empty(k, k.nc.scalar, M, a, 1)
59	def empty(k, engine, M, a, odd):
60	    s = k.sem
~~~

The one error printed in check.log, that of Worker 2, shows one pair: gains_dve's read and PE's turn in bank 1. PE has passed a_in, not q_gain 2. Does a wait on that count order the pair, and does bank 0 between rows_act(4) and up_pe(0) then come up as a second race?

The message is a PsumBankConflict in bank 1: PE writes at oproj.py line 46, called from line 17, while the earlier read of DVE is the copy in gains_dve, load.py line 36. The change put gains_pe, a matmul into bank 1, directly ahead of b_oproj.pe, and gains_dve ahead of b_oproj.dve. PE then waits for a_in at oproj.py line 16 and turns b_mixo into bank_bf(1). a_in follows from a_mix, which ACT raises in attention; DVE's copy comes after attention, the vectors, dve_late and small_dve. PE was synchronized with DVE through instruction 73, the copy is instruction 81. The copy raises q_gain to 2 (the matmul raised it to 1), and PE never waits for that before the turn. The calls of gains_pe and gains_dve set it off.

~~~diff
--- a/src/beit/oproj.py
+++ b/src/beit/oproj.py
@@ -14,6 +14,7 @@
     nc, s, ident, mixo, h2 = k.nc.tensor, k.sem, k.sb("ident"), k.sb("b_mixo"), k.sb("b_h2")
     clock.spin(k, 5, 10)
     nc.wait_ge(s["a_in"], exchange.LANDED * TILES)
+    nc.wait_ge(s["q_gain"], 2)
     turn(nc, (k.bank_bf(0), k.bank_bf(1)), mixo, ident, s["o_p"])
     nc.wait_ge(s["o_d"], 1)
     nc.wait_ge(s["o_a"], 1)
~~~

The conflict of gains_dve and the turn goes away. The check likely still fails, now with a bank conflict in bank 0: PE in q_mlp.up_pe(0), mlp.py line 21, against the ACT read of rows_act(4), tail.py line 69, since no t_a wait stands between them.

~~~text
tile_stack_beit_qwen317_starcoder3.py: 37 modules, 1740 lines
E   concourse.bass_interp.WorkerRaceCondition: Worker process crashed during simulation: 1 (exit code 1), 3 (exit code 1), 4 (exit code 1), 6 (exit code 1), 8 (exit code 1)
E   Worker 1 raised bass_rust.PsumBankConflict: PSUM bank conflict (core 0): PE WRITE(psum_all) and the earlier Activation READ(psum_all) both use PSUM bank 0, partitions 0-31, and nothing orders them: the earlier instruction is Activation instruction #110 and engine PE is only synchronized with Activation instructions through #108. Two engines may not access one 2048-byte PSUM bank within the same 32-partition quadrant at the same time, reads included and whether or not their bytes overlap (here partitions 0-127 on Activation and 0-127 on PE): the bank is one single-ported RAM per partition and the hardware does not arbitrate. On trn2 the NEFF runs to completion and NRT reports TRAINIUM_NC_ERROR_TYPE_PSUM_COLLISION (NRT_EXEC_COMPLETED_WITH_ERR, code 1004), a colliding read can return corrupted data and a colliding Activation or DVE write is mostly dropped; measured for every pairing of a PE write, an Activation read or write and a DVE read or write in one block, clean across quadrants and across banks. Order the two with a semaphore wait, or put them on different banks. (neuron-cc's
E   Prior Instruction I-2154 : ACT Activation wait:S[t_p]>=12 out=[dt.bfloat16@timed_kernel/b_y0_161_set+512:[[640, 128], [1, 128]]] in=[dt.bfloat16@psum_all_set:[[8192, 128], [1, 128]], 0, 1, 0] func=ActivationFunctionType.Copy  update:S[t_a]++1 layer=timed_kernel
E   Current Instruction I-1488 :  PE Matmult wait:S[m_o]>=1 out=[dt.float32@psum_all_set:[[4096, 128], [1, 512]]] in=[dt.bfloat16@timed_kernel/q_wgu_164_set:[[24576, 128], [1, 512]], dt.bfloat16@timed_kernel/q_hx0_189_set:[[2048, 128], [1, 128]]] start_tensor_calc=True stop_tensor_calc=False tile_size=(128, 128) tile_position=(0, 0)  layer=timed_kernel
E   Prior READ AP: PhysicalAccessPattern(ap=[[8192, 128], [1, 128]], offset=0, dtype=dt.bfloat16, dynamic_ap_info=None, memref='psum_all', memsetref='psum_all_set', shape_register=None, bass_ap=None)
E   Current WRITE AP: PhysicalAccessPattern(ap=[[4096, 128], [1, 512]], offset=0, dtype=dt.float32, dynamic_ap_info=None, memref='psum_all', memsetref='psum_all_set', shape_register=None, bass_ap=None)
E   Prior Instruction Traceback:
E     File "test_sim_stack_beit_qwen317_starcoder3.py", line 1161, in test_tile_stack_beit_qwen317_starcoder3
E       _rtest()
E     File "test_sim_stack_beit_qwen317_starcoder3.py", line 867, in test_tile_stack_beit_qwen317_starcoder3
E       _ret = tile_stack_beit_qwen317_starcoder3_kernel(tc, ins, outs)
E     File "src/main.py:58, in tile_stack_beit_qwen317_starcoder3_kernel
E       sections_first__act(k)
E     File "src/sections/first.py:78, in sections_first__act
E       beit_tail__rows_act(k, a)
E     File "src/beit/tail.py:69, in beit_tail__rows_act
E       nc.activation(k.sb("b_y0")[:, a, :], k.bank_bf(a % 2)[:, 0:128], common_kit__ACT.Copy).then_inc(s["t_a"], 1)
E   Current Instruction Traceback:
E     File "test_sim_stack_beit_qwen317_starcoder3.py", line 1161, in test_tile_stack_beit_qwen317_starcoder3
E       _rtest()
E     File "test_sim_stack_beit_qwen317_starcoder3.py", line 867, in test_tile_stack_beit_qwen317_starcoder3
E       _ret = tile_stack_beit_qwen317_starcoder3_kernel(tc, ins, outs)
E     File "src/main.py:57, in tile_stack_beit_qwen317_starcoder3_kernel
E       sections_second__pe(k)
E     File "src/sections/second.py:10, in sections_second__pe
E       qwen_mlp__up_pe(k, 0, lambda: qwen_oproj__sum_pe(k, 1))
E     File "src/qwen/mlp.py:21, in qwen_mlp__up_pe
E       mm = nc.matmul(k.bank(u % 2), k.sb(f"q_hx{a}")[:, j, :], k.sb("q_wgu")[:, c, j, :], start=j == 0, stop=j == qwen_config__FT - 1)
E   (The other workers' errors are in this exception's `raised`, and on stderr.)
1 failed
~~~

The first cause is gone; bank 0 now conflicts between rows_act(4) and up_pe(0), and PE knows ACT only through 108, while the read is 110. t_a counts 2 squares, 2 square outputs and 5 rows, 9 in all. Does waiting for t_a 9 before up_pe(0) let the merged section pass?

The message is a PsumBankConflict in bank 0: PE's first matmul of q_mlp.up_pe(0), mlp.py line 21, writes the bank, and the earlier reader is ACT in rows_act(4), tail.py line 69 (it waits t_p 12 = 4 + 8). PE is synchronized with ACT through instruction 108; the read is 110. The merge of the sections in main.py and the removal of end1 set it off: the deleted loop on SP waited t_a 9 and stood before the second section. up_pe(0) waits for its weights and m_o, which follows h2_in0. t_a is raised by square_act twice, square_out twice and rows_act five times, so 9 means that rows_act(4) is done. The transposes of rows_pe stand earlier on PE, so the new wait cannot hold them up.

~~~diff
--- a/src/sections/second.py
+++ b/src/sections/second.py
@@ -7,6 +7,7 @@
 from src.star import norm as s_norm
 Q, S = q_mlp.M, s_mlp.M
 def pe(k):
+    k.nc.tensor.wait_ge(k.sem["t_a"], 9)
     q_mlp.up_pe(k, 0, lambda: q_oproj.sum_pe(k, 1))
     q_oproj.square_pe(k, 1)
     q_mlp.up_pe(k, 1)
~~~

Both bank conflicts are gone and the check likely passes. What remains open is the memory that second.py's tiles share with those of first.py now that end1 is gone; if the check fails, a race there is the likeliest outcome.

~~~text
tile_stack_beit_qwen317_starcoder3.py: 37 modules, 1741 lines
Relative error of output 0 in the simulator: 3.366e-03
Relative error of output 1 in the simulator: 4.791e-03
Relative error of output 2 in the simulator: 5.373e-03
1 passed
~~~

The fix was run again with one part left out at a time (lines of the changed kernel):
- src/beit/oproj.py:17: needed; without it: E   concourse.bass_interp.WorkerRaceCondition: Worker process crashed during simulation: 1 (exit code 1), 3 (exit code 1), 4 (exit code 1), 5 (exit code 1), 6 (exit code 1), 7 (exit code 1), 8 (exit c
- src/sections/second.py:10: needed; without it: E   concourse.bass_interp.WorkerRaceCondition: Worker process crashed during simulation: 1 (exit code 1), 2 (exit code 1), 3 (exit code 1), 5 (exit code 1), 6 (exit code 1), 8 (exit code 1)

## Why

The change left two reuses of PSUM banks unordered. In bank 1, gains_dve (src/qwen/load.py) reads the new gains matmul's result, and PE turns b_mixo into that bank (src/beit/oproj.py) after waiting for a_in, but not for q_gain 2; the first run stopped on this pair. In bank 0, nothing ordered q_mlp.up_pe(0)'s write after the read of rows_act(4): the merge had removed end1 and the wait for t_a 9 before it; the second run stopped there. With PE waiting for q_gain 2 and t_a 9 the kernel passed, and leaving out either wait brought a WorkerRaceCondition back.

In these runs, the two reuses failed where no wait of PE covered the other engine's preceding read, and both held once PE waited for the count that this read raises.

Read before the verdict: src/sections/first.py:10-89, src/common/consts.py:1-80, src/beit/oproj.py:1-80, src/beit/attn.py:1-80, src/beit/attn.py:79-100, src/beit/tail.py:32-85, src/qwen/mlp.py:1-36, src/beit/ln1.py:6-85.
